# Will this change to a Trainium2 kernel pass its check?

The kernel runs 3 model parts in a row (beit, qwen317, starcoder3) on the 8 cores of one Trainium2 chip. It is written with Tile and Bass and kept as a source tree under src/, which a build step joins into one file. The check builds it, runs it in the instruction-level simulator with the race detector on, and compares the outputs with a reference. The source before the change passes.

## The change

~~~diff
--- a/src/beit/config.py
+++ b/src/beit/config.py
@@ -4,6 +4,6 @@
 EPS = 1e-6
 SCALE = 0.125
 ORDER = (3, 4, 0, 1, 2)
-UNITS = ((3, 1), (4, 1), (0, 3))
-UNIT_OF = (0, 1, 2, 2, 2)
+UNITS = ((3, 1), (4, 1), (0, 2), (2, 1))
+PLACE = ((0, 0), (1, 0), (2, 0), (2, 1), (3, 0))
 
--- a/src/beit/down.py
+++ b/src/beit/down.py
@@ -1,4 +1,4 @@
-from src.beit.config import KH, UNIT_OF
+from src.beit.config import KH, PLACE
 from src.beit.plan import W_DN
 from src.common import groups, parts, stream
 def emit(k, n, g, v, q):
@@ -11,6 +11,6 @@
     groups.tokens(k, [ps[:, 0:512], ps[:, 512:1024]], lambda kt: k["hidT"][:, n % 2, kt, :], lambda kt, h: k["b_wdn"][:, kt, h * 512 : h * 512 + 512], KH)
     sem, value = groups.free(g)
     parts.pack(k, ps, ("mm", g + 1), sem, q)
-    u, at = UNIT_OF[n], max(n - 2, 0) * 128
+    u, at = PLACE[n][0], PLACE[n][1] * 128
     parts.send(k, (sem, value + 2), q, k[f"bs{u}"][:, :, at : at + 128], f"x.s{u}")
 
--- a/src/beit/ln_in.py
+++ b/src/beit/ln_in.py
@@ -39,12 +39,9 @@
 def copy_out(k, i):
     out = k.ps[3][:].bitcast(BF)[:, (i % 2) * 1024 : (i % 2) * 1024 + 1024]
     dst = k["hc"][:, i].rearrange("p k t -> p (k t)")
-    if i % 2:
-        k.act.wait_ge(k.s["l.ev"], i)
-        after(k.act.copy(out=dst, in_=out), k.s["l.pe"], i + 1).then_inc(k.s["l.ev"], 1)
-    else:
-        k.dve.wait_ge(k.s["l.ev"], i)
-        after(k.dve.tensor_copy(out=dst, in_=out), k.s["l.pe"], i + 1).then_inc(k.s["l.ev"], 1)
+    eng, copy = (k.act, k.act.copy) if i == 3 else (k.dve, k.dve.tensor_copy)
+    eng.wait_ge(k.s["l.ev"], i)
+    after(copy(out=dst, in_=out), k.s["l.pe"], i + 1).then_inc(k.s["l.ev"], 1)
 def biases(k):
     pe = k.pe
     pe.wait_ge(k.s["c.gT"], 2)
@@ -60,8 +57,8 @@
     k.dve.wait_ge(k.s["l.fold"], 1)
     k.dve.tensor_scalar(out=k["bqs"][:], in0=k.ps[3][:, 512:513], scalar1=SCALE, scalar2=None, op0=ALU.mult)
     k.dve.tensor_copy(out=k["bcol"][:], in_=k.ps[3][:, 512:515]).then_inc(k.s["l.fold"], 1)
-def fold(k, kt, eng):
+def fold(k, kt):
     w, g = k["b_wqkv"][:, kt, :], k["gT"][:, kt : kt + 1]
-    i = k.act.activation(out=w, in_=w, func=ACTF.Copy, scale=g) if eng is k.act else k.pool.tensor_scalar(out=w, in0=w, scalar1=g, scalar2=None, op0=ALU.mult)
+    i = k.dve.tensor_scalar(out=w, in0=w, scalar1=g, scalar2=None, op0=ALU.mult) if kt < KT // 2 else k.act.activation(out=w, in_=w, func=ACTF.Copy, scale=g)
     after(i, k.s["l.fold"], 2).then_inc(k.s["l.fold"], 1)
 
--- a/src/beit/mid.py
+++ b/src/beit/mid.py
@@ -3,10 +3,10 @@
 from src.common.core import ALU
 from src.common.norms import STEPS
 from src.common.order import after
-from src.common.vectors import BLOCKS, gain
+from src.common.vectors import BEIT, gain
 def prepare(k):
     g = k.pool
-    g.wait_ge(k.s["c.vec"], 16 * BLOCKS)
+    g.wait_ge(k.s["c.vec"], 16 * BEIT)
     g.tensor_tensor(out=k["bl"][:], in0=gain(k, "beit_b_o"), in1=gain(k, "beit_ls_a"), op=ALU.mult).then_inc(k.s["o.pl"], 1)
     g.tensor_tensor(out=k["bm"][:], in0=gain(k, "beit_b_down"), in1=gain(k, "beit_ls_m"), op=ALU.mult).then_inc(k.s["o.pl"], 1)
     g.wait_ge(k.s["c.xo"], 128)
--- a/src/beit/oproj.py
+++ b/src/beit/oproj.py
@@ -1,4 +1,4 @@
-from src.beit.config import UNIT_OF
+from src.beit.config import PLACE
 from src.beit.plan import W_O
 from src.beit.scores import READ
 from src.common import parts, stream
@@ -10,6 +10,6 @@
         i = k.pe.matmul(k.ps[2][:, h * 512 : h * 512 + 512], k["mixT"][:, n % 2, :], k["b_wo"][:, h * 512 : h * 512 + 512], start=True, stop=True)
     i.then_inc(k.s["a.op"], 1)
     parts.pack(k, k.ps[2], ("a.op", n + 1), "r2", n)
-    u, at = UNIT_OF[n], max(n - 2, 0) * 128
+    u, at = PLACE[n][0], PLACE[n][1] * 128
     parts.send(k, ("r2", 2 * (READ + n + 1)), n, k[f"bs{u}"][:, :, at : at + 128], f"x.s{u}")
 
--- a/src/beit/plan.py
+++ b/src/beit/plan.py
@@ -13,12 +13,11 @@
 ]
 FFN = [("fc", (128, 2, KT, 128), BF), ("hid", (128, 2, HID), BF), ("hidT", (128, 2, KH, 128), BF)]
 SEMS = ("c.x0", "c.x1", "c.x2", "c.x3", "c.x4", "c.xo", "c.pb", "l.dv", "l.pl", "l.act", "l.pe", "l.ev", "l.fold", "q.pe", "a.sc", "a.mx", "a.av", "a.dv", "a.t1", "a.me", "a.op", "o.pl")
-FAR = tuple(f"x.s{n}" for n in range(3)) + tuple(f"x.g{n}" for n in range(3)) + ("x.y0",)
+FAR = tuple(f"x.s{n}" for n in range(4)) + tuple(f"x.g{n}" for n in range(4)) + ("x.y0",)
 def place(k):
     arena.place(k, WEIGHTS, arena.WA, arena.WB)
-    for n, (_, tiles) in enumerate(UNITS):
-        arena.place(k, [(f"fr{n}", (128, 8, tiles * 128), BF)], arena.AGX + 2 * n * arena.KIB, arena.RSX)
-        arena.place(k, [(f"bs{n}", (128, 8, tiles * 128), BF)], arena.RSX + 2 * n * arena.KIB, arena.PART)
+    for name, at, limit in (("fr", arena.AGX, arena.RSX), ("bs", arena.RSX, arena.PART)):
+        arena.place(k, [(f"{name}{n}", (128, 8, tiles * 128), BF) for n, (_, tiles) in enumerate(UNITS)], at, limit)
     arena.place(k, FIRST + ATTEND, arena.WD, arena.OWN)
     arena.place(k, FFN, arena.LIVE, arena.END)
 def loads(k):
--- a/src/beit/qkv.py
+++ b/src/beit/qkv.py
@@ -16,12 +16,11 @@
     last = TILES - 1 if not odd else TILES - 2
     sel, w = slice(odd, TILES, 2), (TILES - odd + 1) // 2
     src = lambda n: k.ps[n][:, odd * 512 : odd * 512 + w * 128].rearrange("p (i t) -> p i t", t=128)
-    for h in range(2):
-        e = slice(h * DH, h * DH + DH)
-        i = k.act.activation(out=k["qz"][e, h, sel, :], in_=src(0)[e], func=ACTF.Identity, bias=k["bqs"][e, :], scale=SCALE)
-        after(i, k.s["q.pe"], last + 1)
-    i.then_inc(k.s["r0"], 1)
+    i = k.act.activation(out=k["qz"][0:DH, 0, sel, :], in_=src(0)[0:DH], func=ACTF.Identity, bias=k["bqs"][0:DH, :], scale=SCALE)
+    after(i, k.s["q.pe"], last + 1).then_inc(k.s["r0"], 1)
+    i = k.dve.tensor_scalar(out=k["qz"][DH:128, 1, sel, :], in0=src(0)[DH:128], scalar1=SCALE, scalar2=k["bqs"][DH:128, :], op0=ALU.mult, op1=ALU.add)
+    after(i, k.s["q.pe"], last + 1).then_inc(k.s["r0"], 1)
     i = k.dve.tensor_scalar(out=k["kT"][:, sel, :], in0=src(1), scalar1=k["bcol"][:, 1:2], scalar2=None, op0=ALU.add)
-    after(i, k.s["q.pe"], last + 1).then_inc(k.s["r1"], 1)
-    after(k.act.copy(out=k["v"][:, sel, :], in_=src(2)), k.s["q.pe"], last + 1).then_inc(k.s["r2"], 1)
+    after(i, k.s["q.pe"], last + 1).then_inc(k.s["r1"], 2)
+    after(k.act.copy(out=k["v"][:, sel, :], in_=src(2)), k.s["q.pe"], last + 1).then_inc(k.s["r2"], 2)
 
--- a/src/beit/scores.py
+++ b/src/beit/scores.py
@@ -2,7 +2,7 @@
 from src.common.consts import FILLED
 from src.common.core import ACTF, ALU, AX
 from src.common.order import after
-READ = 1
+READ = 2
 def matmul(k, n, head):
     pe, ps, i = k.pe, k.ps[head], ORDER[n]
     pe.wait_ge(k.s[f"r{head}"], 2 * (READ + n))
--- a/src/beit/up.py
+++ b/src/beit/up.py
@@ -1,26 +1,27 @@
-from src.beit.config import HID, KH, KT, UNIT_OF
+from src.beit.config import HID, KH, KT, PLACE
 from src.beit.plan import W_UP
 from src.common import groups, stream, turn, unfold
 from src.common.core import ACTF
 from src.common.order import after
-def emit(k, n, g):
+def emit(k, n, g, w):
     if n >= 2:
         k.dve.wait_ge(k.s["mm"], UP_GROUP[n - 2] + 1)
-    at = max(n - 2, 0) * 128
-    unfold.emit(k, k["fc"][:, n % 2], k[f"fr{UNIT_OF[n]}"][:, :, at : at + 128], KT, f"x.g{UNIT_OF[n]}", 16)
+    (u, place), slot = PLACE[n], n % 2
+    at = place * 128
+    unfold.emit(k, k["fc"][:, slot], k[f"fr{u}"][:, :, at : at + 128], KT, f"x.g{u}", 16)
     groups.begin(k, g)
     out = groups.pair(k, g)[:, 0:HID]
     if n == 0:
         k.pe.wait_ge(k.s["c.row2"], 32)
     groups.add_row(k, out, k["row_beit_b_up"][:])
-    k.pe.wait_ge(k.s["uf"], n + 1)
+    k.pe.wait_ge(k.s["uf"], w + 1)
     before = (lambda kt: [stream.need(k, W_UP[kt // 4 * 2 + c]) for c in range(2)]) if n == 0 else None
-    groups.tokens(k, [out], lambda kt: k["fc"][:, n % 2, kt, :], lambda kt, _: k["b_wup"][:, kt, :], KT, False, before)
+    groups.tokens(k, [out], lambda kt: k["fc"][:, slot, kt, :], lambda kt, _: k["b_wup"][:, kt, :], KT, False, before)
     sem, value = groups.free(g)
     after(k.act.activation(out=k["hid"][:, n % 2, :], in_=out, func=ACTF.Gelu_apprx_tanh), k.s["mm"], g + 1).then_inc(k.s[sem], 2)
 def turn_hidden(k, n, g, v):
     sem, value = groups.free(g)
     k.pe.wait_ge(k.s[sem], value + 2)
     turn.emit(k, v, k["hidT"][:, n % 2].rearrange("p b t -> p (b t)"), k["hid"][:, n % 2, :], KH)
-UP_GROUP = (0, 1, 4, 5, 7)
+UP_GROUP = (0, 2, 4, 5, 16)
 
--- a/src/common/arena.py
+++ b/src/common/arena.py
@@ -2,7 +2,7 @@
 from src.common.core import BF, F32
 KIB = 1024
 CONST = 16512
-WA = CONST + 18 * KIB
+WA = CONST + 17 * KIB
 WB = WA + 24 * KIB
 WC = WB + 24 * KIB
 WD = WC + 12 * KIB
@@ -10,8 +10,8 @@
 AGX = OWN + 15 * KIB
 RSX = AGX + 18 * KIB
 PART = RSX + 16 * KIB
-LIVE = PART + 8 * KIB
-END = CONST + 207 * KIB
+LIVE = PART + 10 * KIB
+END = CONST + 207 * KIB + 512
 def size(shape, dtype):
     n = 4 if dtype == F32 else 2
     for d in shape[1:]:
--- a/src/common/consts.py
+++ b/src/common/consts.py
@@ -4,7 +4,7 @@
 SEMS = ("c.dve", "c.pool")
 TABLE = [
     ("ident", (128, 128), BF), ("anti", (128, 128), BF), ("mask", (128, 128), BF), ("same", (128, 16), F32), ("mean8", (128, 128), F32),
-    ("ones", (1, 512), BF), ("mhalf", (128, 4), F32), ("warm", (128, 512), BF),
+    ("ones", (1, 512), BF), ("mhalf", (128, 4), F32), ("warm", (128, 512), BF), ("tiny", (128, 8), F32),
 ]
 FILLED = 8
 def emit(k):
@@ -23,6 +23,8 @@
     after(v.tensor_reduce(out=k["same"][:], in_=ident, axis=AX.X, op=ALU.add), k.s["c.pool"], 1).then_inc(dv, 1)
     wide = k["same"][:].unsqueeze(1).to_broadcast([128, 8, 16])
     after(v.tensor_scalar(out=k["mean8"][:].rearrange("p (c t) -> p c t", t=16), in0=wide, scalar1=0.125, scalar2=None, op0=ALU.mult), dv, FILLED + 1).then_inc(dv, 1)
+def table(k, func):
+    k.act.activation(out=k["tiny"][:, 0:1], in_=k["mhalf"][:, 0:1], func=func)
 def busy(k, count, out):
     for _ in range(count):
         k.pe.matmul(out, k["warm"][:, 0:128], k["warm"][:], start=True, stop=True, skip_group_check=True)
--- a/src/common/groups.py
+++ b/src/common/groups.py
@@ -1,5 +1,5 @@
 from src.common.order import RING, after
-USED = 6
+USED = 7
 def pair(k, g):
     return k.ps[g % 3]
 def free(g):
--- a/src/common/order.py
+++ b/src/common/order.py
@@ -1,6 +1,6 @@
 GE = "sem-ge"
 RING = ("r0", "r1", "r2")
-PARTS = 4
+PARTS = 5
 SHARED = RING + ("mm", "tp", "tb", "uf", "ow.pe", "ow.dv", "ow.pl") + tuple(f"ls{n}" for n in range(PARTS)) + ("hs0", "hs1")
 def alloc(k, names):
     for n in names:
--- a/src/common/stream.py
+++ b/src/common/stream.py
@@ -2,12 +2,12 @@
 def alloc(k):
     for r in range(RING):
         k.s[f"w{r}"] = k.tc.alloc_semaphore(f"w{r}")
-def issue(k, first, loads):
+def issue(k, first, loads, depth):
     for n, (dst, src, guard) in enumerate(loads):
         load = first + n
         sem = k.s[f"w{load % RING}"]
-        if load >= RING:
-            k.sp.wait_ge(sem, 16 * (load // RING))
+        if load >= depth:
+            k.sp.wait_ge(k.s[f"w{(load - depth) % RING}"], 16 * ((load - depth) // RING + 1))
         for name, value in guard or ():
             k.sp.wait_ge(k.s[name], value)
         k.sp.dma_start(out=dst, in_=src).then_inc(sem, 16)
--- a/src/common/vectors.py
+++ b/src/common/vectors.py
@@ -3,12 +3,12 @@
     ("beit_b_o", 1), ("beit_ls_a", 1), ("beit_g_m", 1), ("beit_b_m", 1), ("beit_b_down", 1), ("beit_ls_m", 1),
     ("qwen317_g_a", 2), ("qwen317_g_m", 2), ("starcoder3_g_m", 3), ("starcoder3_b_m", 3), ("starcoder3_b_down", 3),
 ]
-BLOCKS = sum(h for _, h in VECS)
-WIDTH = 128 * BLOCKS
+WIDTH = 128 * sum(h for _, h in VECS)
+BEIT, LATER = 6, 13
 COLS = ("beit_g_a", "beit_b_a")
 ROWS = [("beit_b_q", 128), ("beit_b_k", 128), ("beit_b_v", 128), ("beit_b_up", 512), ("starcoder3_b_up", 768)]
 TABLE = [("gains", (128, WIDTH), BF), ("gab", (8, 256), BF), ("gT", (128, 8), F32), ("gqk", (128, 256), BF)] + [("row_" + n, (1, w), BF) for n, w in ROWS]
-SEMS = ("c.ga", "c.vec", "c.row", "c.row2", "c.pe", "c.gT", "c.gqk")
+SEMS = ("c.ga", "c.vec", "c.vec2", "c.row", "c.row2", "c.pe", "c.gT", "c.gqk")
 def at(name):
     start = 0
     for n, h in VECS:
@@ -22,13 +22,15 @@
 def load_columns(k, queue):
     for n, name in enumerate(COLS):
         queue.dma_start(out=k["gab"][:, n * 128 : n * 128 + 128], in_=k.ins[name].rearrange("(c j) -> c j", c=8)).then_inc(k.s["c.ga"], 16)
-def load_gains(k, queue):
+def load_gains(k, queue, layer, sem):
     for name, h in VECS:
-        start, _ = at(name)
-        src = k.ins[name].rearrange("(h c j) -> h c j", h=h, c=8)
-        for n in range(h):
-            wide = src[n].unsqueeze(1).to_broadcast([8, 16, 128])
-            queue.dma_start(out=k["gains"][:, start + n * 128 : start + n * 128 + 128], in_=wide).then_inc(k.s["c.vec"], 16)
+        if name.startswith(layer):
+            start, _ = at(name)
+            src = k.ins[name].rearrange("(h c j) -> h c j", h=h, c=8)
+            for n in range(h):
+                wide = src[n].unsqueeze(1).to_broadcast([8, 16, 128])
+                queue.dma_start(out=k["gains"][:, start + n * 128 : start + n * 128 + 128], in_=wide).then_inc(k.s[sem], 16)
+def load_head_gains(k, queue):
     for n, name in enumerate(("qwen317_g_qn", "qwen317_g_kn")):
         wide = k.ins[name].rearrange("(o d) -> o d", o=1).to_broadcast([128, 128])
         queue.dma_start(out=k["gqk"][:, n * 128 : n * 128 + 128], in_=wide).then_inc(k.s["c.gqk"], 16)
--- a/src/qwen317/gate_up.py
+++ b/src/qwen317/gate_up.py
@@ -21,5 +21,5 @@
     sem, value = groups.free(g)
     k.pe.wait_ge(k.s[sem], value + 2)
     turn.emit(k, v, k["qhidT"][:, j, half * 3 : half * 3 + 3, :].rearrange("p b t -> p (b t)"), k["qhid"][:, half, :], 3)
-QKV_GROUP = (8, 9)
+QKV_GROUP = (6, 8)
 
--- a/src/qwen317/ln_in.py
+++ b/src/qwen317/ln_in.py
@@ -1,7 +1,10 @@
 from src.common import exchange, norms
 from src.common.norms import STEPS
+from src.common.vectors import LATER
 from src.qwen317.config import EPS
 def stats(k, j, u):
+    if j == 0:
+        k.dve.wait_ge(k.s["c.vec2"], 16 * LATER)
     norms.rms_stats(k, u, k["y0"][:, 3 + j, :], 128)
 def mean(k, j, u):
     norms.rms_mean(k, u, EPS)
--- a/src/qwen317/plan.py
+++ b/src/qwen317/plan.py
@@ -17,7 +17,7 @@
     arena.place(k, [("q_wg", (128, KT, HID), BF), ("q_wu", (128, KT, HID), BF)], arena.WD, arena.OWN)
     arena.place(k, [("q_wdn", (128, KH, 2048), BF)], arena.WA, arena.WB)
     at = arena.place(k, FFN, arena.LIVE + 8 * arena.KIB, arena.END)
-    arena.place(k, [("qsil", (128, 2, HALF), F32)], at, arena.END)
+    arena.place(k, [("qsil", (128, 2, HALF), BF)], at, arena.END)
     arena.place(k, [("qp", (128, CHUNKS, HEADS, 256), BF)], arena.RSX + 14 * arena.KIB, arena.PART)
     arena.place(k, [(f"qr{j}", (128, 8, 256), BF) for j in range(CHUNKS)], arena.AGX + 10 * arena.KIB, arena.RSX)
     for j, at in ((0, 0), (1, 10)):
--- a/src/schedule.py
+++ b/src/schedule.py
@@ -1,6 +1,7 @@
 from src import setup
 from src.beit import down, ln_in, mid, mix, oproj, out, plan as beit, qkv, scores, up
 from src.common import arena, consts, order, stream, vectors
+from src.common.core import ACTF
 from src.qwen317 import down as q_down, gate_up, ln_in as q_in, mid as q_mid, mix as q_mix, oproj as q_oproj, out as q_out
 from src.qwen317 import plan as qwen, qkv as q_qkv, scores as q_scores, tables
 from src.starcoder3 import down as s_down, ln_in as s_in, out as s_out, plan as star, up as s_up
@@ -27,10 +28,10 @@
     k.pool.sem_inc(k.s["d." + name], 1)
 def body(k):
     first = setup.first_loads(k)
+    first = stream.issue(k, first, beit.loads(k)[4:] + qwen.loads(k), 4)
     setup.later_loads(k)
-    first = stream.issue(k, first, beit.loads(k)[4:] + qwen.loads(k))
-    first = stream.issue(k, first, qwen.loads_ffn(k, {0: [("a.op", 5), ("x.g1", 16)], 6: [("x.q1", 16)], 24: [("mm", 17), ("x.qf1", 16)]}))
-    stream.issue(k, first, star.loads(k, {0: [("mm", 20)], 18: [("mm", 26)]}))
+    first = stream.issue(k, first, qwen.loads_ffn(k, {0: [("a.op", 5)], 24: [("mm", 18)]}), 2)
+    stream.issue(k, first, star.loads(k, {0: [("mm", 20)], 18: [("mm", 26)]}), 4)
     consts.emit(k)
     beit_qkv(k)
     mid.prepare(k)
@@ -41,33 +42,34 @@
     qwen_ffn(k)
     star_layer(k)
     collected(k, "y2c1", "x.y2c1", 3)
-    for name, count in [("ys", 15), ("hs0", SENDS[0]), ("hs1", SENDS[1])] + [(f"ls{n}", 6) for n in range(4)]:
+    for name, count in [("ys", 15), ("hs0", SENDS[0]), ("hs1", SENDS[1])] + [(f"ls{n}", 24 // 5 + (n < 24 % 5)) for n in range(5)]:
         k.pool.wait_ge(k.s[name], 16 * count)
-SENDS = (5, 4)
+SENDS = (5, 5)
 def beit_qkv(k):
     k.pe.wait_ge(k.s["c.dve"], 1)
-    consts.busy(k, 12, k.ps[2][:, 512:1024])
+    consts.busy(k, 22, k.ps[2][:, 512:1024])
     vectors.columns(k)
-    ln_in.stats(k, 0)
+    consts.means(k)
+    for i in range(2):
+        ln_in.stats(k, i)
+        ln_in.normalize(k, i)
     ln_in.biases(k)
-    ln_in.stats(k, 1)
-    for i in range(2):
-        ln_in.normalize(k, i)
-        for kt in range(2):
-            ln_in.fold(k, 4 * i + 2 * kt, k.act)
-            ln_in.fold(k, 4 * i + 2 * kt + 1, k.pool)
+    for kt in range(8):
+        ln_in.fold(k, kt)
     ln_in.turn(k, 0)
     ln_in.copy_out(k, 0)
     ln_in.turn(k, 1)
     ln_in.copy_out(k, 1)
-    qkv.matmul(k, 0)
     for i in range(2, 5):
         ln_in.stats(k, i)
         ln_in.normalize(k, i)
+        qkv.matmul(k, i - 2)
         ln_in.turn(k, i)
-        ln_in.copy_out(k, i)
-        qkv.matmul(k, i - 1)
-    consts.means(k)
+        if i == 2:
+            ln_in.copy_out(k, 2)
+    ln_in.copy_out(k, 3)
+    ln_in.copy_out(k, 4)
+    qkv.matmul(k, 3)
     qkv.copy_out(k, 1)
     qkv.matmul(k, 4)
     qkv.copy_out(k, 0)
@@ -82,85 +84,94 @@
             mix.flip(k, n - 1)
         if n < 4:
             scores.soft(k, n + 1, 0)
+        if n == 3:
+            mid.mean(k, 0, 0)
         mix.turn_head(k, n, 0)
-        if n == 3:
-            mid.total(k, 0, 0)
-        if n == 4:
-            mid.gather(k, 0, 0, 0)
         if n:
             oproj.emit(k, n - 1)
+        if n == 4:
+            mid.mean(k, 1, 1)
         mix.turn_head(k, n, 1)
         if n < 4:
             scores.matmul(k, n + 1, 1)
             scores.soft(k, n + 1, 1)
+        if n == 2:
+            mid.total(k, 0, 0)
         if n == 3:
-            mid.mean(k, 0, 0)
-        if n == 4:
+            mid.gather(k, 0, 0, 0)
+        mix.emit(k, n)
+        if n == 3:
             mid.total(k, 1, 1)
-        mix.emit(k, n)
-    mid.mean(k, 1, 1)
+    consts.table(k, ACTF.Gelu_apprx_tanh)
+    mid.gather(k, 1, 1, 0)
+def beit_ffn(k):
+    up.emit(k, 0, 0, 0)
     mix.flip(k, 4)
     oproj.emit(k, 4)
-    mid.gather(k, 1, 1, 0)
-def beit_ffn(k):
+    up.turn_hidden(k, 0, 0, 10)
     mid.total(k, 2, 2)
-    up.emit(k, 0, 0)
+    down.emit(k, 0, 1, 10, 5)
+    up.emit(k, 1, 2, 1)
     mid.mean(k, 2, 2)
-    up.emit(k, 1, 1)
+    up.turn_hidden(k, 1, 2, 11)
     mid.gather(k, 2, 2, 1)
-    up.turn_hidden(k, 0, 0, 10)
-    down.emit(k, 0, 2, 10, 5)
-    up.turn_hidden(k, 1, 1, 11)
     down.emit(k, 1, 3, 11, 6)
-    up.emit(k, 2, 4)
-    up.emit(k, 3, 5)
     hand_over(k, 0, 3)
-    up.turn_hidden(k, 2, 4, 12)
     q_in.mean(k, 0, 3)
-    down.emit(k, 2, 6, 12, 7)
+    up.emit(k, 2, 4, 2)
     q_in.gather(k, 0, 3, 1)
     hand_over(k, 1, 4)
-    up.turn_hidden(k, 3, 5, 13)
-    up.emit(k, 4, 7)
+    up.emit(k, 3, 5, 3)
     q_in.mean(k, 1, 4)
+    up.turn_hidden(k, 2, 4, 12)
 def hand_over(k, j, u):
     out.total(k, j, u, True)
     out.collect(k, j, u)
     q_in.stats(k, j, u)
 def qwen_attention(k):
-    q_qkv.matmul(k, 0, 8, 5)
+    q_qkv.matmul(k, 0, 6, 4)
     q_in.gather(k, 1, 4, 2)
-    q_qkv.rotate(k, 0, 8)
+    q_qkv.rotate(k, 0, 6)
+    down.emit(k, 2, 7, 12, 7)
     q_qkv.scale(k, 0)
-    up.turn_hidden(k, 4, 7, 14)
-    q_qkv.matmul(k, 1, 9, 6)
-    q_qkv.turn_rows(k, 0, 15)
-    q_scores.matmul(k, 0, 10, 15)
-    q_qkv.rotate(k, 1, 9)
-    q_scores.exp(k, 0, 10)
-    down.emit(k, 3, 11, 13, 8)
-    q_mix.divide(k, 0, 10)
+    up.turn_hidden(k, 3, 5, 13)
+    q_qkv.turn_rows(k, 0, 14)
+    q_qkv.matmul(k, 1, 8, 5)
+    q_scores.matmul(k, 0, 9, 14)
+    q_qkv.rotate(k, 1, 8)
+    q_scores.exp(k, 0, 9)
+    mid.total(k, 3, 5)
+    q_mix.divide(k, 0, 9)
+    q_mix.emit(k, 0, 15, 10)
     q_qkv.scale(k, 1)
-    q_mix.emit(k, 0, 16, 12)
-    q_qkv.turn_rows(k, 1, 17)
-    q_scores.matmul(k, 1, 13, 17)
+    q_oproj.emit(k, 0, 0, 10, 11, 8)
+    mid.mean(k, 3, 5)
+    q_oproj.emit(k, 0, 1, 10, 12, 9)
+    q_qkv.turn_rows(k, 1, 16)
+    q_scores.matmul(k, 1, 13, 16)
     q_scores.exp(k, 1, 13)
-    q_oproj.emit(k, 0, 0, 12, 14, 9)
-    q_oproj.emit(k, 0, 1, 12, 15, 10)
+    mid.gather(k, 3, 5, 2)
+    down.emit(k, 3, 14, 13, 10)
     q_mix.divide(k, 1, 13)
-    down.emit(k, 4, 16, 14, 11)
-    q_mix.emit(k, 1, 18, 17)
-    q_oproj.emit(k, 1, 0, 17, 18, 12)
-    q_oproj.emit(k, 1, 1, 17, 19, 13)
-    for j, (u, sends) in enumerate(((5, 2), (6, 3))):
-        q_mid.total(k, j, u)
-        q_mid.mean(k, j, u)
-        q_mid.gather(k, j, u, sends)
+    q_mix.emit(k, 1, 17, 15)
+    up.emit(k, 4, 16, 6)
+    q_oproj.emit(k, 1, 0, 15, 17, 11)
+    q_oproj.emit(k, 1, 1, 15, 18, 12)
+    consts.table(k, ACTF.Silu)
+    q_mid.total(k, 0, 6)
+    q_mid.mean(k, 0, 6)
+    up.turn_hidden(k, 4, 16, 18)
+    q_mid.gather(k, 0, 6, 3)
+    down.emit(k, 4, 19, 18, 13)
+    gate_up.rows(k, 0)
+    q_mid.total(k, 1, 7)
+    q_mid.mean(k, 1, 7)
+    q_mid.gather(k, 1, 7, 3)
 def qwen_ffn(k):
-    gate_up.rows(k, 0)
     gate_up.emit(k, 0, 0, 20, 7)
-    out.total(k, 2, 7, False)
-    out.collect(k, 2, 7)
+    for n in (2, 3):
+        out.total(k, n, n + 6, False)
+        out.collect(k, n, n + 6)
     gate_up.emit(k, 0, 1, 21, 7)
     gate_up.rows(k, 1)
     gate_up.turn_hidden(k, 0, 0, 20, 19)
@@ -170,36 +181,36 @@
     q_down.emit(k, 0, 1, 24, 20, 15)
     gate_up.turn_hidden(k, 1, 0, 22, 21)
     gate_up.emit(k, 1, 1, 25, 8)
-    q_out.total(k, 0, 8)
-    q_out.collect(k, 0, 8)
-    s_in.stats(k, 0, 8)
+    q_out.total(k, 0, 10)
+    q_out.collect(k, 0, 10)
+    s_in.stats(k, 0, 10)
     gate_up.turn_hidden(k, 1, 1, 25, 22)
     collected(k, "y0", "x.y0", 5)
-    s_in.mean(k, 0, 8)
+    s_in.mean(k, 0, 10)
     q_down.emit(k, 1, 0, 26, 22, 16)
-    s_in.gather(k, 0, 8, 4)
+    s_in.gather(k, 0, 10, 4)
     q_down.emit(k, 1, 1, 27, 22, 17)
 def star_layer(k):
     s_up.rows(k, 0)
     s_up.emit(k, 0, 28, 9)
-    q_out.total(k, 1, 9)
-    q_out.collect(k, 1, 9)
-    s_in.stats(k, 1, 9)
+    q_out.total(k, 1, 11)
+    q_out.collect(k, 1, 11)
+    s_in.stats(k, 1, 11)
     s_up.turn_hidden(k, 0, 0, 28, 23)
-    s_in.mean(k, 1, 9)
+    s_in.mean(k, 1, 11)
     s_up.turn_hidden(k, 0, 1, 28, 24)
-    s_in.gather(k, 1, 9, 3)
+    s_in.gather(k, 1, 11, 4)
     s_down.emit(k, 0, 0, 29, 24, 18)
     s_down.emit(k, 0, 1, 30, 24, 19)
     s_down.emit(k, 0, 2, 31, 24, 20)
     s_up.rows(k, 1)
     s_up.emit(k, 1, 32, 10)
     collected(k, "y1", "x.y1", 4)
-    s_out.emit(k, 0, 10)
+    s_out.emit(k, 0, 12)
     s_up.turn_hidden(k, 1, 0, 32, 25)
     s_up.turn_hidden(k, 1, 1, 32, 26)
     for h in range(3):
         s_down.emit(k, 1, h, 33 + h, 26, 21 + h)
     collected(k, "y2c0", "x.y2c0", 3)
-    s_out.emit(k, 1, 11)
+    s_out.emit(k, 1, 13)
 
--- a/src/setup.py
+++ b/src/setup.py
@@ -23,17 +23,21 @@
     vectors.load_rows(k, k.act, QKV_ROWS, "c.row")
     ln_in.load(k, k.sp, (0, 1))
     weights = beit.loads(k)
-    first = stream.issue(k, 0, weights[0:3])
+    first = stream.issue(k, 0, weights[0:3], 6)
     ln_in.load(k, k.sp, (2, 3, 4))
     row = k.ins["beit_pos_bias"]
     for head in range(2):
         src = bass.AP(tensor=row, offset=head * 1279, ap=[[1, 128], [1, 1152]])
         k.sp.dma_start(out=k["pb"][:, head, :], in_=src).then_inc(k.s["c.pb"], 16)
-    return stream.issue(k, first, weights[3:4])
-def later_loads(k):
-    vectors.load_gains(k, k.sp)
+    first = stream.issue(k, first, weights[3:4], 6)
+    vectors.load_gains(k, k.sp, "beit", "c.vec")
     ln_in.load_owned(k, k.sp)
     vectors.load_rows(k, k.sp, [n for n, _ in vectors.ROWS if n not in QKV_ROWS], "c.row2")
+    return first
+def later_loads(k):
+    vectors.load_head_gains(k, k.sp)
     tables.load(k, k.sp)
+    for layer in ("qwen317", "starcoder3"):
+        vectors.load_gains(k, k.sp, layer, "c.vec2")
 QKV_ROWS = ("beit_b_q", "beit_b_k", "beit_b_v")
 
~~~

## Review

The diff rewrites copy_out and fold in src/beit/ln_in.py and reorders their calls in beit_qkv, so c.gT, l.fold, l.ev and l.pe may be counted in another order. This read is to find out who increments and waits on these semaphores, and which PSUM columns of ps[3] the turn, biases and copy_out use.

~~~text
$ cat -n src/beit/ln_in.py | sed -n '1,70p'
1	import concourse.bass as bass
2	from src.beit.config import EPS, KT, SCALE, TILES
3	from src.beit.plan import W_QKV
4	from src.common import stream
5	from src.common.core import ACTF, ALU, BF
6	from src.common.order import after
7	def load(k, queue, tiles):
8	    for i in tiles:
9	        queue.dma_start(out=k["x"][:, i, :], in_=k.ins["beit_x"][i * 128 : i * 128 + 128, :]).then_inc(k.s[f"c.x{i}"], 16)
10	def load_owned(k, queue):
11	    pid = queue.partition_id()
12	    x = k.ins["beit_x"].rearrange("(i t) (c j) -> c t i j", i=TILES, c=8)
13	    for c in range(8):
14	        queue.dma_start(out=k["xo"][c * 16 : c * 16 + 16, :, :], in_=x[c, bass.ds(pid * 16, 16), :, :]).then_inc(k.s["c.xo"], 16)
15	def stats(k, i):
16	    v, g, dv, pl, d = k.dve, k.pool, k.s["l.dv"], k.s["l.pl"], 4 * i
17	    st = k["st12"][:, i % 2, :]
18	    for n in range(2):
19	        after(v.bn_stats(out=st[:, n * 6 : n * 6 + 6], in_=k["x"][:, i, n * 512 : n * 512 + 512]), k.s[f"c.x{i}"], 16).then_inc(dv, 1)
20	    after(v.bn_aggr(out=k["mv2"][:, i, :], in_=st), dv, d + 2).then_inc(dv, 1)
21	    after(v.tensor_scalar(out=k["ve1"][:, i : i + 1], in0=k["mv2"][:, i, 1:2], scalar1=EPS, scalar2=None, op0=ALU.add), dv, d + 3).then_inc(dv, 1)
22	    nm, rs = k["nm1"][:, i : i + 1], k["rs1"][:, i : i + 1]
23	    after(g.tensor_scalar(out=nm, in0=k["mv2"][:, i, 0:1], scalar1=-1.0, scalar2=None, op0=ALU.mult), dv, d + 3).then_inc(pl, 1)
24	    after(g.tensor_tensor(out=rs, in0=k["ve1"][:, i : i + 1], in1=k["mhalf"][:, 0:1], op=ALU.pow), dv, d + 4).then_inc(pl, 1)
25	    after(g.tensor_tensor(out=nm, in0=nm, in1=rs, op=ALU.mult), pl, 3 * i + 2).then_inc(pl, 1)
26	def normalize(k, i):
27	    if i >= 2:
28	        k.act.wait_ge(k.s["l.pe"], i - 1)
29	    a = k.act.activation(out=k["xn"][:, i % 2, :], in_=k["x"][:, i, :], func=ACTF.Identity, bias=k["nm1"][:, i : i + 1], scale=k["rs1"][:, i : i + 1])
30	    after(a, k.s["l.pl"], 3 * i + 3).then_inc(k.s["l.act"], 1)
31	def turn(k, i):
32	    k.pe.wait_ge(k.s["l.act"], i + 1)
33	    if i >= 2:
34	        k.pe.wait_ge(k.s["l.ev"], i - 1)
35	    out = k.ps[3][:].bitcast(BF)[:, (i % 2) * 1024 : (i % 2) * 1024 + 1024]
36	    for kt in range(KT):
37	        t = k.pe.transpose(out[:, kt * 128 : kt * 128 + 128], k["xn"][:, i % 2, kt * 128 : kt * 128 + 128], k["ident"][:])
38	    t.then_inc(k.s["l.pe"], 1)
39	def copy_out(k, i):
40	    out = k.ps[3][:].bitcast(BF)[:, (i % 2) * 1024 : (i % 2) * 1024 + 1024]
41	    dst = k["hc"][:, i].rearrange("p k t -> p (k t)")
42	    if i % 2:
43	        k.act.wait_ge(k.s["l.ev"], i)
44	        after(k.act.copy(out=dst, in_=out), k.s["l.pe"], i + 1).then_inc(k.s["l.ev"], 1)
45	    else:
46	        k.dve.wait_ge(k.s["l.ev"], i)
47	        after(k.dve.tensor_copy(out=dst, in_=out), k.s["l.pe"], i + 1).then_inc(k.s["l.ev"], 1)
48	def biases(k):
49	    pe = k.pe
50	    pe.wait_ge(k.s["c.gT"], 2)
51	    for load in W_QKV:
52	        stream.need(k, load)
53	    pe.wait_ge(k.s["c.row"], 48)
54	    for n, row in enumerate(("row_beit_b_q", "row_beit_b_k", "row_beit_b_v")):
55	        out = k.ps[3][:, 512 + n : 513 + n]
56	        for kt in range(KT):
57	            pe.matmul(out, k["b_wqkv"][:, kt, n * 128 : n * 128 + 128], k["bT"][:, kt : kt + 1], start=kt == 0, stop=False, skip_group_check=True)
58	        i = pe.matmul(out, k[row][:], k["ones"][:, 0:1], start=False, stop=True, skip_group_check=True)
59	    i.then_inc(k.s["l.fold"], 1)
60	    k.dve.wait_ge(k.s["l.fold"], 1)
61	    k.dve.tensor_scalar(out=k["bqs"][:], in0=k.ps[3][:, 512:513], scalar1=SCALE, scalar2=None, op0=ALU.mult)
62	    k.dve.tensor_copy(out=k["bcol"][:], in_=k.ps[3][:, 512:515]).then_inc(k.s["l.fold"], 1)
63	def fold(k, kt, eng):
64	    w, g = k["b_wqkv"][:, kt, :], k["gT"][:, kt : kt + 1]
65	    i = k.act.activation(out=w, in_=w, func=ACTF.Copy, scale=g) if eng is k.act else k.pool.tensor_scalar(out=w, in0=w, scalar1=g, scalar2=None, op0=ALU.mult)
66	    after(i, k.s["l.fold"], 2).then_inc(k.s["l.fold"], 1)
~~~

Lines 20-66 show l.dv and l.pl counted by stats, l.act by normalize, l.pe by turn, l.ev by copy_out, l.fold by biases and fold. turn(1) writes the ps[3] half holding columns 512:515 that DVE reads at 61-62; turn line 32 waits on l.act alone for tile 1. The diff puts normalize(1) before the folds that wait for l.fold 2. Hazards: that read, l.fold counts, moved stream depth, arena, ring counts, unit collectives. Which other lines touch l.fold, l.act, l.ev, or allocate ps?

~~~text
$ grep -rnE 'l\.fold|l\.act|l\.ev|l\.pe|c\.gT|\.ps = |k\.ps\b.*(alloc|psum)|psum|def after|race' src
src/common/arena.py:27:    k.ps = [k.nc.alloc_psum_tensor(f"pair{p}", [128, 1024], F32) for p in range(4)]
src/common/core.py:14:        self.ps = []
src/common/order.py:14:def after(inst, sem, value):
src/common/vectors.py:11:SEMS = ("c.ga", "c.vec", "c.row", "c.row2", "c.pe", "c.gT", "c.gqk")
src/common/vectors.py:47:    k.dve.tensor_copy(out=k["gT"][:], in_=out[:, 0:8]).then_inc(k.s["c.gT"], 1)
src/common/vectors.py:48:    k.dve.tensor_copy(out=k["bT"][:], in_=out[:, 8:16]).then_inc(k.s["c.gT"], 1)
src/beit/mix.py:20:    after(v.reciprocal(out=k["rcp"][:, n % 2, :], in_=k["psum"][:, n % 2, :]), k.s["r1"], done(n)).then_inc(dv, 1)
src/beit/plan.py:12:    ("psum", (128, 2, HEADS), F32), ("rcp", (128, 2, HEADS), F32), ("mixn", (128, 2, 128), BF), ("mixT", (128, 2, 128), BF), ("nmax", (128, 2, HEADS), F32), ("p", (128, 2, HEADS, T), BF),
src/beit/plan.py:15:SEMS = ("c.x0", "c.x1", "c.x2", "c.x3", "c.x4", "c.xo", "c.pb", "l.dv", "l.pl", "l.act", "l.pe", "l.ev", "l.fold", "q.pe", "a.sc", "a.mx", "a.av", "a.dv", "a.t1", "a.me", "a.op", "o.pl")
src/beit/ln_in.py:28:        k.act.wait_ge(k.s["l.pe"], i - 1)
src/beit/ln_in.py:30:    after(a, k.s["l.pl"], 3 * i + 3).then_inc(k.s["l.act"], 1)
src/beit/ln_in.py:32:    k.pe.wait_ge(k.s["l.act"], i + 1)
src/beit/ln_in.py:34:        k.pe.wait_ge(k.s["l.ev"], i - 1)
src/beit/ln_in.py:38:    t.then_inc(k.s["l.pe"], 1)
src/beit/ln_in.py:43:        k.act.wait_ge(k.s["l.ev"], i)
src/beit/ln_in.py:44:        after(k.act.copy(out=dst, in_=out), k.s["l.pe"], i + 1).then_inc(k.s["l.ev"], 1)
src/beit/ln_in.py:46:        k.dve.wait_ge(k.s["l.ev"], i)
src/beit/ln_in.py:47:        after(k.dve.tensor_copy(out=dst, in_=out), k.s["l.pe"], i + 1).then_inc(k.s["l.ev"], 1)
src/beit/ln_in.py:50:    pe.wait_ge(k.s["c.gT"], 2)
src/beit/ln_in.py:59:    i.then_inc(k.s["l.fold"], 1)
src/beit/ln_in.py:60:    k.dve.wait_ge(k.s["l.fold"], 1)
src/beit/ln_in.py:62:    k.dve.tensor_copy(out=k["bcol"][:], in_=k.ps[3][:, 512:515]).then_inc(k.s["l.fold"], 1)
src/beit/ln_in.py:66:    after(i, k.s["l.fold"], 2).then_inc(k.s["l.fold"], 1)
src/beit/scores.py:23:    i = k.act.activation(out=k["p"][:, n % 2, head, :], in_=k.ps[head][:, 0:T], func=ACTF.Exp, bias=m, scale=1.0, accum_out=k["psum"][:, n % 2, head : head + 1])
src/beit/qkv.py:6:    pe.wait_ge(k.s["l.ev"], i + 1)
src/beit/qkv.py:8:        pe.wait_ge(k.s["l.fold"], 2 + KT)
~~~

The grep answered: l.fold rises in ln_in.py 59, 62, 66 and qkv.py 8 waits for it; ps is four raw PSUM pairs of 1024 F32 (arena.py 27). ps[3] columns 512:515 lie in the half that turn(1) writes. Next from the diff's arena hunk: do the moved WA, LIVE and END and the new PART size keep regions inside their limits, and who asserts?

~~~text
$ cat -n src/common/arena.py | sed -n '1,50p'
1	from concourse import mybir
2	from src.common.core import BF, F32
3	KIB = 1024
4	CONST = 16512
5	WA = CONST + 18 * KIB
6	WB = WA + 24 * KIB
7	WC = WB + 24 * KIB
8	WD = WC + 12 * KIB
9	OWN = WD + 48 * KIB
10	AGX = OWN + 15 * KIB
11	RSX = AGX + 18 * KIB
12	PART = RSX + 16 * KIB
13	LIVE = PART + 8 * KIB
14	END = CONST + 207 * KIB
15	def size(shape, dtype):
16	    n = 4 if dtype == F32 else 2
17	    for d in shape[1:]:
18	        n *= d
19	    return n
20	def place(k, table, at, limit):
21	    for name, shape, dtype in table:
22	        k.t[name] = k.nc.alloc_sbuf_tensor_at(name, list(shape), dtype, offset=at)
23	        at += -(-size(shape, dtype) // 32) * 32
24	        assert at <= limit, (name, at, limit)
25	    return at
26	def banks(k):
27	    k.ps = [k.nc.alloc_psum_tensor(f"pair{p}", [128, 1024], F32) for p in range(4)]
28	def turn_bank(k, n):
29	    return k.ps[3][:].bitcast(BF)[:, 0:n]
30	def own_bank(k, a, b):
31	    return k.ps[3][:, 512 + a : 512 + b]
32	def own_rows(k, a, b):
33	    return k.ps[3][:].bitcast(BF)[:, 1024 + a : 1024 + b]
34	def slab(nc):
35	    return nc.sbuf_tensor("arena", [128, END - CONST], mybir.dt.uint8)
~~~

From the same hunk and the plan.py hunk: bs units start at RSX and fr units at AGX, and new lists place four units. This read is to find what the beit plan places in WD, LIVE, AGX and RSX, with sizes, and whether the four units fit their limits.

~~~text
$ cat -n src/beit/plan.py | sed -n '1,40p'
1	from src.beit.config import HEADS, HID, KH, KT, T, TILES, UNITS
2	from src.common import arena, stream
3	from src.common.core import BF, F32
4	WEIGHTS = [("b_wqkv", (128, KT, 384), BF), ("b_wo", (128, 1024), BF), ("b_wup", (128, KT, HID), BF), ("b_wdn", (128, KH, 1024), BF)]
5	OWNED = [("xo", (128, TILES, 128), BF), ("xb", (128, TILES, 128), F32), ("y0", (128, TILES, 128), BF), ("bl", (128, 128), F32), ("bm", (128, 128), F32)]
6	FIRST = [
7	    ("x", (128, TILES, 1024), BF), ("xn", (128, 2, 1024), BF), ("hc", (128, TILES, KT, 128), BF), ("st12", (128, 2, 12), F32), ("mv2", (128, TILES, 2), F32),
8	    ("ve1", (128, TILES), F32), ("rs1", (128, TILES), F32), ("nm1", (128, TILES), F32), ("bT", (128, 8), BF), ("bcol", (128, 3), F32), ("bqs", (128, 1), F32),
9	]
10	ATTEND = [
11	    ("v", (128, TILES, 128), BF), ("qz", (128, HEADS, TILES, 128), BF), ("kT", (128, TILES, 128), BF), ("pb", (128, HEADS, 1152), BF), ("pt", (128, HEADS, T), BF),
12	    ("psum", (128, 2, HEADS), F32), ("rcp", (128, 2, HEADS), F32), ("mixn", (128, 2, 128), BF), ("mixT", (128, 2, 128), BF), ("nmax", (128, 2, HEADS), F32), ("p", (128, 2, HEADS, T), BF),
13	]
14	FFN = [("fc", (128, 2, KT, 128), BF), ("hid", (128, 2, HID), BF), ("hidT", (128, 2, KH, 128), BF)]
15	SEMS = ("c.x0", "c.x1", "c.x2", "c.x3", "c.x4", "c.xo", "c.pb", "l.dv", "l.pl", "l.act", "l.pe", "l.ev", "l.fold", "q.pe", "a.sc", "a.mx", "a.av", "a.dv", "a.t1", "a.me", "a.op", "o.pl")
16	FAR = tuple(f"x.s{n}" for n in range(3)) + tuple(f"x.g{n}" for n in range(3)) + ("x.y0",)
17	def place(k):
18	    arena.place(k, WEIGHTS, arena.WA, arena.WB)
19	    for n, (_, tiles) in enumerate(UNITS):
20	        arena.place(k, [(f"fr{n}", (128, 8, tiles * 128), BF)], arena.AGX + 2 * n * arena.KIB, arena.RSX)
21	        arena.place(k, [(f"bs{n}", (128, 8, tiles * 128), BF)], arena.RSX + 2 * n * arena.KIB, arena.PART)
22	    arena.place(k, FIRST + ATTEND, arena.WD, arena.OWN)
23	    arena.place(k, FFN, arena.LIVE, arena.END)
24	def loads(k):
25	    i, out = k.ins, []
26	    for n, name in enumerate(("q", "k", "v")):
27	        out.append((k["b_wqkv"][:, :, n * 128 : n * 128 + 128], i["beit_w_" + name].rearrange("(k p) n -> p k n", p=128), None))
28	    out.append((k["b_wo"][:], i["beit_w_o"][:, :], None))
29	    up, down = i["beit_w_up"].rearrange("(k p) n -> p k n", p=128), i["beit_w_down"].rearrange("(k p) n -> p k n", p=128)
30	    return out + stream.blocks(k["b_wup"], up, KT, 4, HID) + stream.blocks(k["b_wdn"], down, KH, KH, 1024)
31	W_QKV, W_O, W_UP, W_DN, W_END = range(0, 3), 3, range(4, 8), range(8, 12), 12
~~~

Arena.place asserts each end against its limit (line 24), and beit/plan.py gives four units 10 KiB as before. Still open from the diff: whether CONST to WA (now 17 KiB), PART to LIVE (10 KiB) and LIVE to END hold their contents. Which lines place tables in these regions, and what are they called with?

~~~text
$ grep -rnE 'arena\.(place|CONST|WA|PART|LIVE|slab|size)|^(TABLE|FFN|FIRST|OWNED|EARLY|WEIGHTS|SLOTS) = |^ *\(?\[?\("[a-z0-9_]+", \(' src
src/starcoder3/plan.py:6:    arena.place(k, [("s_wup", (128, KT, HID), BF)], arena.WB, arena.WD)
src/starcoder3/plan.py:7:    arena.place(k, [("s_wdn", (128, 6, 3072), BF)], arena.WD, arena.OWN)
src/starcoder3/plan.py:8:    arena.place(k, [(f"sr{j}", (128, 8, 384), BF) for j in range(CHUNKS)], arena.AGX, arena.RSX)
src/starcoder3/plan.py:9:    arena.place(k, [(f"ss{j}", (128, 8, 384), BF) for j in range(CHUNKS)], arena.RSX + 4 * arena.KIB, arena.PART)
src/starcoder3/plan.py:10:    arena.place(k, [(f"sc{j}", (128, KT, 128), BF) for j in range(CHUNKS)], arena.LIVE, arena.LIVE + 12 * arena.KIB)
src/starcoder3/plan.py:11:    arena.place(k, [(f"y2g{j}", (128, D), BF) for j in range(CHUNKS)], arena.LIVE, arena.LIVE + 12 * arena.KIB)
src/starcoder3/plan.py:12:    arena.place(k, [("y2", (128, CHUNKS, 384), BF), ("shid", (128, CHUNKS, 2, 384), BF)], arena.WA, arena.WB)
src/qwen317/plan.py:5:OWNED = [("qx2", (128, CHUNKS, 256), F32), ("y1", (128, CHUNKS, 256), BF)]
src/qwen317/plan.py:7:    ("qraw", (128, CHUNKS, 512), BF), ("qa", (128, CHUNKS, 384), BF), ("qb", (128, CHUNKS, 384), BF), ("qrow", (128, CHUNKS, 384), BF), ("qkT", (128, CHUNKS, 3, 128), BF),
src/qwen317/plan.py:8:    ("qpt", (128, 512), BF), ("qmixT", (128, 2, 256), BF),
src/qwen317/plan.py:9:    ("qsq", (128, 3, 128), BF), ("qsum", (128, CHUNKS, 2), F32), ("qrc", (128, CHUNKS, 2), F32), ("qss", (128, CHUNKS, 4), F32), ("qrs", (128, CHUNKS, 4), F32), ("qsc", (128, CHUNKS, 2), F32), ("qnm", (128, CHUNKS, 2), F32), ("qbi", (128, CHUNKS, 2), F32),
src/qwen317/plan.py:11:FFN = [("qc0", (128, KT, 128), BF), ("qc1", (128, KT, 128), BF), ("qhid", (128, 2, HALF), BF), ("qhidT", (128, 2, KH, 128), BF)]
src/qwen317/plan.py:15:    arena.place(k, ATTEND, arena.WC, arena.WD)
src/qwen317/plan.py:16:    arena.place(k, [("q_wqkv", (128, KT, 512), BF), ("q_wo", (128, HEADS, 2048), BF)], arena.WB, arena.WC)
src/qwen317/plan.py:17:    arena.place(k, [("q_wg", (128, KT, HID), BF), ("q_wu", (128, KT, HID), BF)], arena.WD, arena.OWN)
src/qwen317/plan.py:18:    arena.place(k, [("q_wdn", (128, KH, 2048), BF)], arena.WA, arena.WB)
src/qwen317/plan.py:19:    at = arena.place(k, FFN, arena.LIVE + 8 * arena.KIB, arena.END)
src/qwen317/plan.py:20:    arena.place(k, [("qsil", (128, 2, HALF), F32)], at, arena.END)
src/qwen317/plan.py:21:    arena.place(k, [("qp", (128, CHUNKS, HEADS, 256), BF)], arena.RSX + 14 * arena.KIB, arena.PART)
src/qwen317/plan.py:22:    arena.place(k, [(f"qr{j}", (128, 8, 256), BF) for j in range(CHUNKS)], arena.AGX + 10 * arena.KIB, arena.RSX)
src/qwen317/plan.py:24:        arena.place(k, [(f"qs{j}", (128, 8, 256), BF)], arena.RSX + at * arena.KIB, arena.PART)
src/schedule.py:9:    with arena.slab(nc):
src/common/parts.py:4:TABLE = [("part", (128, PARTS, 1024), BF)]
src/common/consts.py:5:TABLE = [
src/common/consts.py:6:    ("ident", (128, 128), BF), ("anti", (128, 128), BF), ("mask", (128, 128), BF), ("same", (128, 16), F32), ("mean8", (128, 128), F32),
src/common/consts.py:7:    ("ones", (1, 512), BF), ("mhalf", (128, 4), F32), ("warm", (128, 512), BF),
src/common/vectors.py:10:TABLE = [("gains", (128, WIDTH), BF), ("gab", (8, 256), BF), ("gT", (128, 8), F32), ("gqk", (128, 256), BF)] + [("row_" + n, (1, w), BF) for n, w in ROWS]
src/common/norms.py:6:TABLE = [("st6", (128, 3, 18), F32), ("mv", (128, 3, 2), F32), ("sq", (128, 3), F32), ("ms", (128, 6), F32), ("mm", (128, 6), F32), ("ve", (128, 3), F32),
src/common/norms.py:7:         ("rstd", (128, 3), F32), ("xa", (128, 384), F32), ("rows", (128, 384), BF), ("tmp", (128, 384), F32), ("hs", (128, 2, 384), BF)]
src/beit/plan.py:4:WEIGHTS = [("b_wqkv", (128, KT, 384), BF), ("b_wo", (128, 1024), BF), ("b_wup", (128, KT, HID), BF), ("b_wdn", (128, KH, 1024), BF)]
src/beit/plan.py:5:OWNED = [("xo", (128, TILES, 128), BF), ("xb", (128, TILES, 128), F32), ("y0", (128, TILES, 128), BF), ("bl", (128, 128), F32), ("bm", (128, 128), F32)]
src/beit/plan.py:6:FIRST = [
src/beit/plan.py:7:    ("x", (128, TILES, 1024), BF), ("xn", (128, 2, 1024), BF), ("hc", (128, TILES, KT, 128), BF), ("st12", (128, 2, 12), F32), ("mv2", (128, TILES, 2), F32),
src/beit/plan.py:8:    ("ve1", (128, TILES), F32), ("rs1", (128, TILES), F32), ("nm1", (128, TILES), F32), ("bT", (128, 8), BF), ("bcol", (128, 3), F32), ("bqs", (128, 1), F32),
src/beit/plan.py:11:    ("v", (128, TILES, 128), BF), ("qz", (128, HEADS, TILES, 128), BF), ("kT", (128, TILES, 128), BF), ("pb", (128, HEADS, 1152), BF), ("pt", (128, HEADS, T), BF),
src/beit/plan.py:12:    ("psum", (128, 2, HEADS), F32), ("rcp", (128, 2, HEADS), F32), ("mixn", (128, 2, 128), BF), ("mixT", (128, 2, 128), BF), ("nmax", (128, 2, HEADS), F32), ("p", (128, 2, HEADS, T), BF),
src/beit/plan.py:14:FFN = [("fc", (128, 2, KT, 128), BF), ("hid", (128, 2, HID), BF), ("hidT", (128, 2, KH, 128), BF)]
src/beit/plan.py:18:    arena.place(k, WEIGHTS, arena.WA, arena.WB)
src/beit/plan.py:20:        arena.place(k, [(f"fr{n}", (128, 8, tiles * 128), BF)], arena.AGX + 2 * n * arena.KIB, arena.RSX)
src/beit/plan.py:21:        arena.place(k, [(f"bs{n}", (128, 8, tiles * 128), BF)], arena.RSX + 2 * n * arena.KIB, arena.PART)
(45 lines in all)
~~~

The grep (45 lines in all, 40 printed) showed part in common/parts.py 4, norms tables at norms.py 6-7, and users of LIVE, but not the placing of the constants. From the setup.py hunk: this read is to find which tables lie between CONST and WA, PART and LIVE, and OWN and AGX, and in which order the loads, gains and semaphores are set up.

~~~text
$ cat -n src/setup.py | sed -n '1,45p'
1	import concourse.bass as bass
2	from src.beit import ln_in, plan as beit
3	from src.common import arena, consts, norms, order, parts, stream, vectors
4	from src.common.core import BF
5	from src.qwen317 import plan as qwen, tables
6	from src.starcoder3 import plan as star
7	def place(k):
8	    at = arena.place(k, consts.TABLE + vectors.TABLE + qwen.TABLES, arena.CONST, arena.WA)
9	    arena.place(k, beit.OWNED + qwen.OWNED + norms.TABLE, arena.OWN, arena.AGX)
10	    arena.place(k, parts.TABLE, arena.PART, arena.LIVE)
11	    beit.place(k)
12	    qwen.place(k)
13	    star.place(k)
14	    arena.banks(k)
15	    for name, tokens, width in (("y0", 640, 1024), ("y1", 256, 2048)):
16	        k.dram[name] = k.nc.dram_tensor(name + "_rows", [tokens, width], BF)
17	def semaphores(k):
18	    order.alloc_far(k, beit.FAR + qwen.FAR + star.FAR)
19	    order.alloc(k, order.SHARED + consts.SEMS + vectors.SEMS + beit.SEMS + qwen.SEMS + ("ys", "d.y0", "d.y1", "d.y2c0", "d.y2c1", "d.end"))
20	    stream.alloc(k)
21	def first_loads(k):
22	    vectors.load_columns(k, k.act)
23	    vectors.load_rows(k, k.act, QKV_ROWS, "c.row")
24	    ln_in.load(k, k.sp, (0, 1))
25	    weights = beit.loads(k)
26	    first = stream.issue(k, 0, weights[0:3])
27	    ln_in.load(k, k.sp, (2, 3, 4))
28	    row = k.ins["beit_pos_bias"]
29	    for head in range(2):
30	        src = bass.AP(tensor=row, offset=head * 1279, ap=[[1, 128], [1, 1152]])
31	        k.sp.dma_start(out=k["pb"][:, head, :], in_=src).then_inc(k.s["c.pb"], 16)
32	    return stream.issue(k, first, weights[3:4])
33	def later_loads(k):
34	    vectors.load_gains(k, k.sp)
35	    ln_in.load_owned(k, k.sp)
36	    vectors.load_rows(k, k.sp, [n for n, _ in vectors.ROWS if n not in QKV_ROWS], "c.row2")
37	    tables.load(k, k.sp)
38	QKV_ROWS = ("beit_b_q", "beit_b_k", "beit_b_v")
~~~

Lines 8-11 place consts, vectors and qwen.TABLES from CONST to WA, the owned rows to AGX, and five parts (10 KiB) from PART to LIVE. What is the size of qwen.TABLES, and do qc, qhid, qhidT and a BF16 qsil fit from LIVE + 8 KiB to END, which is now 23.5 KiB above LIVE?

~~~text
$ cat -n src/qwen317/plan.py | sed -n '1,50p'
1	from src.common import arena, stream
2	from src.common.core import BF, F32
3	from src.qwen317.config import CHUNKS, D, HALF, HEADS, HID, KH, KT
4	TABLES = [("cos", (128, CHUNKS, 64), BF), ("sin", (128, CHUNKS, 64), BF), ("rot1", (128, CHUNKS, 384), BF), ("rot2", (128, CHUNKS, 384), BF)]
5	OWNED = [("qx2", (128, CHUNKS, 256), F32), ("y1", (128, CHUNKS, 256), BF)]
6	ATTEND = [
7	    ("qraw", (128, CHUNKS, 512), BF), ("qa", (128, CHUNKS, 384), BF), ("qb", (128, CHUNKS, 384), BF), ("qrow", (128, CHUNKS, 384), BF), ("qkT", (128, CHUNKS, 3, 128), BF),
8	    ("qpt", (128, 512), BF), ("qmixT", (128, 2, 256), BF),
9	    ("qsq", (128, 3, 128), BF), ("qsum", (128, CHUNKS, 2), F32), ("qrc", (128, CHUNKS, 2), F32), ("qss", (128, CHUNKS, 4), F32), ("qrs", (128, CHUNKS, 4), F32), ("qsc", (128, CHUNKS, 2), F32), ("qnm", (128, CHUNKS, 2), F32), ("qbi", (128, CHUNKS, 2), F32),
10	]
11	FFN = [("qc0", (128, KT, 128), BF), ("qc1", (128, KT, 128), BF), ("qhid", (128, 2, HALF), BF), ("qhidT", (128, 2, KH, 128), BF)]
12	SEMS = ("n.cs", "n.rot", "n.act", "n.dv", "n.pl", "n.ex", "n.pn")
13	FAR = ("x.q0", "x.q1", "x.qs0", "x.qs1", "x.qf0", "x.qf1", "x.y1")
14	def place(k):
15	    arena.place(k, ATTEND, arena.WC, arena.WD)
16	    arena.place(k, [("q_wqkv", (128, KT, 512), BF), ("q_wo", (128, HEADS, 2048), BF)], arena.WB, arena.WC)
17	    arena.place(k, [("q_wg", (128, KT, HID), BF), ("q_wu", (128, KT, HID), BF)], arena.WD, arena.OWN)
18	    arena.place(k, [("q_wdn", (128, KH, 2048), BF)], arena.WA, arena.WB)
19	    at = arena.place(k, FFN, arena.LIVE + 8 * arena.KIB, arena.END)
20	    arena.place(k, [("qsil", (128, 2, HALF), F32)], at, arena.END)
21	    arena.place(k, [("qp", (128, CHUNKS, HEADS, 256), BF)], arena.RSX + 14 * arena.KIB, arena.PART)
22	    arena.place(k, [(f"qr{j}", (128, 8, 256), BF) for j in range(CHUNKS)], arena.AGX + 10 * arena.KIB, arena.RSX)
23	    for j, at in ((0, 0), (1, 10)):
24	        arena.place(k, [(f"qs{j}", (128, 8, 256), BF)], arena.RSX + at * arena.KIB, arena.PART)
25	def loads(k):
26	    out = []
27	    for name, w, at, step in (("q", 256, 0, 4), ("k", 128, 256, 8), ("v", 128, 384, 8)):
28	        out += stream.blocks(k["q_wqkv"][:, :, at : at + w], weight(k, name), KT, step, w)
29	    return out + stream.blocks(k["q_wo"], weight(k, "o"), HEADS, HEADS, D, 512)
30	def loads_ffn(k, guards):
31	    gate, up = (stream.blocks(k[dst], weight(k, name), KT, 4, HID) for dst, name in (("q_wg", "gate"), ("q_wu", "up")))
32	    both = [x for n in range(0, len(gate), 3) for x in gate[n : n + 3] + up[n : n + 3]]
33	    return stream.guarded(both + stream.blocks(k["q_wdn"], weight(k, "down"), KH, KH, D), guards)
34	def weight(k, name):
35	    return k.ins["qwen317_w_" + name].rearrange("(k p) n -> p k n", p=128)
36	W_QKV, W_O, W_GU, W_DN, W_END = range(12, 20), range(20, 24), range(24, 48), range(48, 56), 56
~~~

qwen.TABLES is 256+256+1536+1536 = 3584 bytes, and line 18 places q_wdn from WA to WB, over b_wdn, and line 33 loads it from load 24 of loads_ffn onward. KT, HID and HALF were not printed, so the FFN fit stays open. New guard for load 24 is mm 18, yet down.emit(4) reads b_wdn in group 19. What do stream.blocks, guarded and issue do with guards and depth, so that q_wdn could write early?

~~~text
$ cat -n src/common/stream.py | sed -n '1,50p'
1	RING = 6
2	def alloc(k):
3	    for r in range(RING):
4	        k.s[f"w{r}"] = k.tc.alloc_semaphore(f"w{r}")
5	def issue(k, first, loads):
6	    for n, (dst, src, guard) in enumerate(loads):
7	        load = first + n
8	        sem = k.s[f"w{load % RING}"]
9	        if load >= RING:
10	            k.sp.wait_ge(sem, 16 * (load // RING))
11	        for name, value in guard or ():
12	            k.sp.wait_ge(k.s[name], value)
13	        k.sp.dma_start(out=dst, in_=src).then_inc(sem, 16)
14	    return first + len(loads)
15	def blocks(dst, src, kt, step, width, cut=256):
16	    return [(dst[:, a : a + step, c : min(c + cut, width)], src[:, a : a + step, c : min(c + cut, width)], None) for a in range(0, kt, step) for c in range(0, width, cut)]
17	def guarded(loads, guards):
18	    return [(dst, src, guards.get(n)) for n, (dst, src, _) in enumerate(loads)]
19	def need(k, load):
20	    k.pe.wait_ge(k.s[f"w{load % RING}"], 16 * (load // RING + 1))
~~~

Lines 5-18 show guards waited by SP before one load, later loads in queue order, so mm 18 is the only guard on mm before the first q_wdn block; SP also waits there for a w ring semaphore (lines 9-10). From the "mm" guard in the schedule.py hunk: who increments mm, and does anything else count it or read b_wdn, so that mm 18 could already imply down.emit(4)?

~~~text
$ grep -rnE '"mm"\]|\("mm"|b_wdn|q_wdn|def (begin|free|tokens|add_row|pair)|USED' src
src/starcoder3/down.py:14:    parts.pack(k, ps, ("mm", g + 1), sem, q)
src/starcoder3/up.py:19:        after(k.act.activation(out=k["shid"][:, j, n, :], in_=out, func=ACTF.Gelu_apprx_tanh), k.s["mm"], g + 1).then_inc(k.s[sem], 1)
src/qwen317/down.py:12:                  lambda kt, n: k["q_wdn"][:, kt, h * 1024 + n * 512 : h * 1024 + n * 512 + 512], KH)
src/qwen317/down.py:14:    parts.pack(k, ps, ("mm", g + 1), sem, q)
src/qwen317/mix.py:28:    i.then_inc(k.s["mm"], 1)
src/qwen317/mix.py:30:    after(k.dve.tensor_copy(out=k["qmixT"][:, j, :], in_=ps[:, 0:256]), k.s["mm"], g + 1).then_inc(k.s[sem], 2)
src/qwen317/plan.py:18:    arena.place(k, [("q_wdn", (128, KH, 2048), BF)], arena.WA, arena.WB)
src/qwen317/plan.py:33:    return stream.guarded(both + stream.blocks(k["q_wdn"], weight(k, "down"), KH, KH, D), guards)
src/qwen317/scores.py:14:    i.then_inc(k.s["mm"], 1)
src/qwen317/scores.py:16:    after(k.dve.tensor_reduce(out=k["qnm"][:, j, :], in_=s, axis=AX.X, op=ALU.max, negate=True), k.s["mm"], g + 1).then_inc(k.s["n.ex"], 1)
src/qwen317/qkv.py:20:    after(k.act.copy(out=raw, in_=ps[:, 0:512]), k.s["mm"], g + 1).then_inc(act, 1)
src/qwen317/gate_up.py:7:    k.dve.wait_ge(k.s["mm"], QKV_GROUP[j] + 1)
src/qwen317/gate_up.py:17:    after(k.act.activation(out=k["qsil"][:, half, :], in_=ps[:, 0:HALF], func=ACTF.Silu), k.s["mm"], g + 1).then_inc(k.s[sem], 1)
src/qwen317/oproj.py:15:    parts.pack(k, ps, ("mm", g + 1), sem, q)
src/schedule.py:32:    first = stream.issue(k, first, qwen.loads_ffn(k, {0: [("a.op", 5), ("x.g1", 16)], 6: [("x.q1", 16)], 24: [("mm", 17), ("x.qf1", 16)]}))
src/schedule.py:33:    stream.issue(k, first, star.loads(k, {0: [("mm", 20)], 18: [("mm", 26)]}))
src/common/groups.py:2:USED = 6
src/common/groups.py:3:def pair(k, g):
src/common/groups.py:5:def free(g):
src/common/groups.py:6:    return RING[g % 3], 2 * (USED + g // 3)
src/common/groups.py:7:def begin(k, g):
src/common/groups.py:10:def tokens(k, outs, lhs, rhs, kt, first=True, before=None):
src/common/groups.py:16:    last.then_inc(k.s["mm"], 1)
src/common/groups.py:17:def add_row(k, out, row):
src/common/order.py:4:SHARED = RING + ("mm", "tp", "tb", "uf", "ow.pe", "ow.dv", "ow.pl") + tuple(f"ls{n}" for n in range(PARTS)) + ("hs0", "hs1")
src/common/norms.py:6:TABLE = [("st6", (128, 3, 18), F32), ("mv", (128, 3, 2), F32), ("sq", (128, 3), F32), ("ms", (128, 6), F32), ("mm", (128, 6), F32), ("ve", (128, 3), F32),
src/common/norms.py:30:    ps, mm = arena.own_bank(k, STATS, STATS + 2 * n), k["mm"]
src/common/norms.py:46:            i = v.scalar_tensor_tensor(out=k["xa"][:, r * w + at * 128 : r * w + at * 128 + 128], in0=x[:, h * 128 : h * 128 + 128], scalar=k["mm"][:, r : r + 1],
src/beit/down.py:11:    groups.tokens(k, [ps[:, 0:512], ps[:, 512:1024]], lambda kt: k["hidT"][:, n % 2, kt, :], lambda kt, h: k["b_wdn"][:, kt, h * 512 : h * 512 + 512], KH)
src/beit/down.py:13:    parts.pack(k, ps, ("mm", g + 1), sem, q)
src/beit/plan.py:4:WEIGHTS = [("b_wqkv", (128, KT, 384), BF), ("b_wo", (128, 1024), BF), ("b_wup", (128, KT, HID), BF), ("b_wdn", (128, KH, 1024), BF)]
src/beit/plan.py:30:    return out + stream.blocks(k["b_wup"], up, KT, 4, HID) + stream.blocks(k["b_wdn"], down, KH, KH, 1024)
src/beit/up.py:8:        k.dve.wait_ge(k.s["mm"], UP_GROUP[n - 2] + 1)
src/beit/up.py:20:    after(k.act.activation(out=k["hid"][:, n % 2, :], in_=out, func=ACTF.Gelu_apprx_tanh), k.s["mm"], g + 1).then_inc(k.s[sem], 2)
~~~

groups.py 16, qwen317/mix.py 28 and scores.py 14 raise mm once per group; beit/down.py 11 is the reader of b_wdn, so mm 18 leaves group 19 outstanding. qkv.py 20 has a copy waiting mm g+1. Both suspected overlaps, turn(1) on the bias columns and q_wdn on b_wdn, depend on how accesses are ordered: by what rule does the library's race detector flag them?

~~~text
$ grep -rnE '[Rr]ace.?(detect|condition|check)|detect_race|happens.before|vector.clock' lib/concourse
(library or docs, not printed)
~~~

The grep did not show the flagging rule. From the hunk renumbering unit arguments u: two out.total calls (u 8 and 9) now run without a mean. Does any ow.pe, ow.dv or ow.pl count depend on u so that the run could block first?

~~~text
$ cat -n src/common/norms.py | sed -n '1,68p'
1	from src.common import arena
2	from src.common.core import ALU, BF, CORES, F32
3	from src.common.order import after
4	from src.common.vectors import gain
5	STEPS = 12
6	TABLE = [("st6", (128, 3, 18), F32), ("mv", (128, 3, 2), F32), ("sq", (128, 3), F32), ("ms", (128, 6), F32), ("mm", (128, 6), F32), ("ve", (128, 3), F32),
7	         ("rstd", (128, 3), F32), ("xa", (128, 384), F32), ("rows", (128, 384), BF), ("tmp", (128, 384), F32), ("hs", (128, 2, 384), BF)]
8	STATS = 384
9	def total(k, u, slots, w, recv, pieces, steps=1):
10	    k.pe.wait_ge(k.s["ow.dv"], STEPS * u)
11	    k.pe.wait_ge(k.s[recv], 16 * pieces)
12	    for r in range(CORES):
13	        i = k.pe.matmul(arena.own_bank(k, 0, w), k["ident"][:], slots[:, r, :], start=r == 0, stop=r == CORES - 1)
14	    i.then_inc(k.s["ow.pe"], steps)
15	def ln_stats(k, u, rows, blocks):
16	    v, dv, d, n = k.dve, k.s["ow.dv"], STEPS * u, len(rows)
17	    for r, x in enumerate(rows):
18	        for at, h in enumerate(blocks):
19	            i = after(v.bn_stats(out=k["st6"][:, r, at * 6 : at * 6 + 6], in_=x[:, h * 128 : h * 128 + 128]), dv, d + 2)
20	    i.then_inc(dv, 1)
21	    for r in range(n):
22	        i = after(v.bn_aggr(out=k["mv"][:, r, :], in_=k["st6"][:, r, 0 : 6 * len(blocks)]), dv, d + 3)
23	    i.then_inc(dv, 1)
24	    mean, var = k["mv"][:, 0:n, 0], k["mv"][:, 0:n, 1]
25	    after(v.tensor_tensor(out=k["sq"][:, 0:n], in0=mean, in1=mean, op=ALU.mult), dv, d + 4).then_inc(dv, 1)
26	    v.tensor_copy(out=k["ms"][:, 0:n], in_=mean)
27	    after(v.tensor_tensor(out=k["ms"][:, n : 2 * n], in0=k["sq"][:, 0:n], in1=var, op=ALU.add), dv, d + 5).then_inc(dv, 1)
28	def ln_mean(k, u, n, eps):
29	    v, dv, d = k.dve, k.s["ow.dv"], STEPS * u
30	    ps, mm = arena.own_bank(k, STATS, STATS + 2 * n), k["mm"]
31	    k.pe.wait_ge(dv, d + 6)
32	    k.pe.matmul(ps, k["mean8"][:], k["ms"][:, 0 : 2 * n], start=True, stop=True).then_inc(k.s["ow.pe"], 1)
33	    after(v.tensor_copy(out=mm[:, 0 : 2 * n], in_=ps), k.s["ow.pe"], 3 * u + 2).then_inc(dv, 1)
34	    after(v.tensor_tensor(out=k["sq"][:, 0:n], in0=mm[:, 0:n], in1=mm[:, 0:n], op=ALU.mult), dv, d + 7).then_inc(dv, 1)
35	    i = v.scalar_tensor_tensor(out=k["ve"][:, 0:n], in0=mm[:, n : 2 * n], scalar=eps, in1=k["sq"][:, 0:n], op0=ALU.add, op1=ALU.subtract)
36	    after(i, dv, d + 8).then_inc(dv, 1)
37	    power(k, u, n)
38	def power(k, u, n):
39	    i = k.pool.tensor_tensor(out=k["rstd"][:, 0:n], in0=k["ve"][:, 0:n], in1=k["mhalf"][:, 0:n], op=ALU.pow)
40	    after(i, k.s["ow.dv"], STEPS * u + 9).then_inc(k.s["ow.pl"], 1)
41	def ln_rows(k, u, rows, blocks, g, b):
42	    v, dv, w = k.dve, k.s["ow.dv"], 128 * len(blocks)
43	    for r, x in enumerate(rows):
44	        for at, h in enumerate(blocks):
45	            c = slice(at * 128, at * 128 + 128)
46	            i = v.scalar_tensor_tensor(out=k["xa"][:, r * w + at * 128 : r * w + at * 128 + 128], in0=x[:, h * 128 : h * 128 + 128], scalar=k["mm"][:, r : r + 1],
47	                                       in1=gain(k, g)[:, c], op0=ALU.subtract, op1=ALU.mult)
48	    i.then_inc(dv, 1)
49	    v.wait_ge(k.s["ow.pl"], u + 1)
50	    for r in range(len(rows)):
51	        c = slice(r * w, r * w + w)
52	        i = v.scalar_tensor_tensor(out=k["rows"][:, c], in0=k["xa"][:, c], scalar=k["rstd"][:, r : r + 1], in1=gain(k, b), op0=ALU.mult, op1=ALU.add)
53	        after(i, dv, STEPS * u + 10)
54	    i.then_inc(dv, 1)
55	def rms_stats(k, u, x, w):
56	    i = k.dve.scalar_tensor_tensor(out=k["tmp"][:, 0:w], in0=x, scalar=1.0 / w, in1=x, op0=ALU.mult, op1=ALU.mult, accum_out=k["ms"][:, 0:1])
57	    after(i, k.s["ow.dv"], STEPS * u + 2).then_inc(k.s["ow.dv"], 4)
58	def rms_mean(k, u, eps):
59	    ps = arena.own_bank(k, STATS, STATS + 1)
60	    k.pe.wait_ge(k.s["ow.dv"], STEPS * u + 6)
61	    k.pe.matmul(ps, k["mean8"][:], k["ms"][:, 0:1], start=True, stop=True).then_inc(k.s["ow.pe"], 1)
62	    i = k.dve.tensor_scalar(out=k["ve"][:, 0:1], in0=ps, scalar1=eps, scalar2=None, op0=ALU.add)
63	    after(i, k.s["ow.pe"], 3 * u + 2).then_inc(k.s["ow.dv"], 3)
64	    power(k, u, 1)
65	def rms_rows(k, u, x, blocks, g):
66	    k.dve.wait_ge(k.s["ow.pl"], u + 1)
67	    for at, h in enumerate(blocks):
68	        c = slice(at * 128, at * 128 + 128)
~~~

total waits ow.dv 12u (line 10), the mean lines wait ow.pe 3u+2 (33, 63) and the rows lines ow.pl u+1 (49, 66), so these waits count on 12, 3 and 1 per u for ow.dv, ow.pe and ow.pl. Whether the two totals with no mean do that is not shown here. src.beit.out, imported in schedule.py, holds out.total and collect: does the False case pad ow.pe, ow.dv and ow.pl for u 8 and 9?

~~~text
$ cat -n src/beit/out.py | sed -n '1,45p'
1	from src.beit.config import UNITS
2	from src.beit.mid import tiles_of
3	from src.common import exchange, norms
4	from src.common.core import ALU
5	from src.common.norms import STEPS
6	from src.common.order import after
7	from src.common.vectors import gain
8	def total(k, n, u, norm):
9	    v, dv, tiles = k.dve, k.s["ow.dv"], UNITS[n][1]
10	    w = 128 * tiles
11	    norms.total(k, u, k[f"bs{n}"], w, f"x.s{n}", 2 * tiles, 1 if norm else 3)
12	    tmp, ps = (t.rearrange("p (i j) -> p i j", i=tiles) for t in (k["tmp"][:, 0:w], k.ps[3][:, 512 : 512 + w]))
13	    ls = gain(k, "beit_ls_m").unsqueeze(1).to_broadcast([128, tiles, 128])
14	    after(v.tensor_tensor(out=tmp, in0=ps, in1=ls, op=ALU.mult), k.s["ow.pe"], 3 * u + (1 if norm else 3)).then_inc(dv, 1)
15	    v.wait_ge(k.s["o.pl"], 4 + n)
16	    i = v.tensor_tensor(out=tiles_of(k, "y0", n), in0=tmp, in1=tiles_of(k, "xb", n), op=ALU.add)
17	    after(i, dv, STEPS * u + 1).then_inc(dv, 1 if norm else STEPS - 1)
18	    if not norm:
19	        k.pool.wait_ge(dv, STEPS * (u + 1))
20	        k.pool.sem_inc(k.s["ow.pl"], 1)
21	def collect(k, n, u):
22	    k.pool.wait_ge(k.s["ow.dv"], STEPS * u + 2)
23	    first, tiles = UNITS[n]
24	    for i in range(first, first + tiles):
25	        exchange.collect(k, k.dram["y0"][i * 128 : i * 128 + 128, :], k["y0"][:, i, :], "x.y0", "ys")
~~~

beit/out.py 11-20 pads a total without mean: ow.pe by 3, ow.dv by 1 + 11 = 12, ow.pl by 1, so u 8 and 9 keep the counts. tiles_of, the o.pl increments, exchange, the pair ring and the FFN sizes stay unread and open. The question for this run: do the two overlaps that lost their order, the bias columns and b_wdn, end it as a race?

## Verdict

1. Change: beit_qkv now emits normalize(0) and normalize(1) before biases and the folds; load 24 of qwen.loads_ffn (first q_wdn block) waits for mm 18, and down.emit(4) becomes group 19.
2. Bias columns: PE puts biases in ps[3] F32 columns 512:515, and DVE reads them (ln_in.py 55-62). turn(1) writes BF16 columns 1024:2048 of ps[3], the same bytes (line 35). Before, normalize(1) stood on ACT behind the folds waiting for l.fold 2, so l.act 2 implied that DVE had read. Now normalize(1) waits for l.pl 6 alone; turn(1) waits for l.act 2 (line 32), and line 33 skips l.ev for tile 1. Nothing read orders the PE write after the DVE read.
3. b_wdn: q_wdn occupies WA to WB, over b_wdn (qwen plan 18, beit plan 18). mm rises once per group; mm 18 covers groups 0 to 17. beit/down.py 11 reads b_wdn in group 19. Before, mm 17 covered that reader, group 16. A second unordered overlap.
4. Closed: constants are 12704 + 3584 = 16288 of 17408 bytes; parts take 10 KiB of 10; the padded totals keep the ow counts (beit/out.py 11-20).
5. Open: FFN sizes, o.pl counts, exchange and pair-ring order, so a deadlock or refusal at build is not excluded. Hazard 2 weighs most: data race likely.

Forecast: data race.

## The check

~~~text
tile_stack_beit_qwen317_starcoder3.py: 44 modules, 1275 lines
E   concourse.bass_interp.WorkerRaceCondition: Worker process crashed during simulation: 1 (exit code 1), 2 (exit code 1), 3 (exit code 1), 4 (exit code 1), 5 (exit code 1), 6 (exit code 1), 7 (exit code 1), 8 (exit code 1)
E   Worker 1 raised bass_rust.PsumBankConflict: PSUM bank conflict (core 0): PE WRITE(pair3) and the earlier DVE READ(pair3) both use PSUM bank 7, partitions 0-31, and nothing orders them: the earlier instruction is DVE instruction #22 and engine PE is only synchronized with DVE instructions through #20. Two engines may not access one 2048-byte PSUM bank within the same 32-partition quadrant at the same time, reads included and whether or not their bytes overlap (here partitions 0-127 on DVE and 0-127 on PE): the bank is one single-ported RAM per partition and the hardware does not arbitrate. On trn2 the NEFF runs to completion and NRT reports TRAINIUM_NC_ERROR_TYPE_PSUM_COLLISION (NRT_EXEC_COMPLETED_WITH_ERR, code 1004), a colliding read can return corrupted data and a colliding Activation or DVE write is mostly dropped; measured for every pairing of a PE write, an Activation read or write and a DVE read or write in one block, clean across quadrants and across banks. Order the two with a semaphore wait, or put them on different banks. (neuron-cc's scheduler fences such pairs, in a p
E   Prior Instruction I-534 : DVE TensorCopy out=[dt.float32@timed_kernel/bcol_156_set:[[3, 128], [1, 3]]] in=[dt.float32@pair3_set+512:[[1024, 128], [1, 3]]]  update:S[l_fold]++1 layer=timed_kernel
E   Current Instruction I-555 :  PE Matmult wait:S[l_act]>=2 out=[dt.bfloat16@pair3_set+1024:[[2048, 128], [1, 128]]] in=[dt.bfloat16@timed_kernel/ident_94_set:[[128, 128], [1, 128]], dt.bfloat16@timed_kernel/xn_148_set+1024:[[2048, 128], [1, 128]]] start_tensor_calc=True stop_tensor_calc=True is_transpose=True tile_size=(128, 128) tile_position=(0, 0)  layer=timed_kernel
E   Prior READ AP: PhysicalAccessPattern(ap=[[1024, 128], [1, 3]], offset=512, dtype=dt.float32, dynamic_ap_info=None, memref='pair3', memsetref='pair3_set', shape_register=None, bass_ap=None)
E   Current WRITE AP: PhysicalAccessPattern(ap=[[2048, 128], [1, 128]], offset=1024, dtype=dt.bfloat16, dynamic_ap_info=None, memref='pair3', memsetref='pair3_set', shape_register=None, bass_ap=None)
E   Prior Instruction Traceback:
E     File "test_sim_stack_beit_qwen317_starcoder3.py", line 1161, in test_tile_stack_beit_qwen317_starcoder3
E       _rtest()
E     File "test_sim_stack_beit_qwen317_starcoder3.py", line 867, in test_tile_stack_beit_qwen317_starcoder3
E       _ret = tile_stack_beit_qwen317_starcoder3_kernel(tc, ins, outs)
E     File "src/main.py:12, in tile_stack_beit_qwen317_starcoder3_kernel
E       schedule__run(common_core__Core(tc, ins, outs))
E     File "src/schedule.py:15, in schedule__run
E       schedule__body(k)
E     File "src/schedule.py:36, in schedule__body
E       schedule__beit_qkv(k)
E     File "src/schedule.py:56, in schedule__beit_qkv
E       beit_ln_in__biases(k)
E     File "src/beit/ln_in.py:59, in beit_ln_in__biases
E       k.dve.tensor_copy(out=k["bcol"][:], in_=k.ps[3][:, 512:515]).then_inc(k.s["l.fold"], 1)
E   Current Instruction Traceback:
E     File "test_sim_stack_beit_qwen317_starcoder3.py", line 1161, in test_tile_stack_beit_qwen317_starcoder3
E       _rtest()
E     File "test_sim_stack_beit_qwen317_starcoder3.py", line 867, in test_tile_stack_beit_qwen317_starcoder3
E       _ret = tile_stack_beit_qwen317_starcoder3_kernel(tc, ins, outs)
E     File "src/main.py:12, in tile_stack_beit_qwen317_starcoder3_kernel
E       schedule__run(common_core__Core(tc, ins, outs))
E     File "src/schedule.py:15, in schedule__run
E       schedule__body(k)
E     File "src/schedule.py:36, in schedule__body
E       schedule__beit_qkv(k)
E     File "src/schedule.py:61, in schedule__beit_qkv
E       beit_ln_in__turn(k, 1)
E     File "src/beit/ln_in.py:37, in beit_ln_in__turn
E       t = k.pe.transpose(out[:, kt * 128 : kt * 128 + 128], k["xn"][:, i % 2, kt * 128 : kt * 128 + 128], k["ident"][:])
E   (The other workers' errors are in this exception's `raised`, and on stderr.)
1 failed
~~~

## Finding the cause

The run answered that the bias overlap fires as a PSUM conflict: PE write of turn(1), waiting for l_act 2, after the DVE bcol read in bank 7. The b_wdn overlap was not reached. This read of the changed src/schedule.py asks whether load 24 still carries mm 18.

~~~text
$ cat -n src/schedule.py | sed -n '29,84p'
29	def body(k):
30	    first = setup.first_loads(k)
31	    first = stream.issue(k, first, beit.loads(k)[4:] + qwen.loads(k), 4)
32	    setup.later_loads(k)
33	    first = stream.issue(k, first, qwen.loads_ffn(k, {0: [("a.op", 5)], 24: [("mm", 18)]}), 2)
34	    stream.issue(k, first, star.loads(k, {0: [("mm", 20)], 18: [("mm", 26)]}), 4)
35	    consts.emit(k)
36	    beit_qkv(k)
37	    mid.prepare(k)
38	    tables.emit(k)
39	    beit_attention(k)
40	    beit_ffn(k)
41	    qwen_attention(k)
42	    qwen_ffn(k)
43	    star_layer(k)
44	    collected(k, "y2c1", "x.y2c1", 3)
45	    for name, count in [("ys", 15), ("hs0", SENDS[0]), ("hs1", SENDS[1])] + [(f"ls{n}", 24 // 5 + (n < 24 % 5)) for n in range(5)]:
46	        k.pool.wait_ge(k.s[name], 16 * count)
47	SENDS = (5, 5)
48	def beit_qkv(k):
49	    k.pe.wait_ge(k.s["c.dve"], 1)
50	    consts.busy(k, 22, k.ps[2][:, 512:1024])
51	    vectors.columns(k)
52	    consts.means(k)
53	    for i in range(2):
54	        ln_in.stats(k, i)
55	        ln_in.normalize(k, i)
56	    ln_in.biases(k)
57	    for kt in range(8):
58	        ln_in.fold(k, kt)
59	    ln_in.turn(k, 0)
60	    ln_in.copy_out(k, 0)
61	    ln_in.turn(k, 1)
62	    ln_in.copy_out(k, 1)
63	    for i in range(2, 5):
64	        ln_in.stats(k, i)
65	        ln_in.normalize(k, i)
66	        qkv.matmul(k, i - 2)
67	        ln_in.turn(k, i)
68	        if i == 2:
69	            ln_in.copy_out(k, 2)
70	    ln_in.copy_out(k, 3)
71	    ln_in.copy_out(k, 4)
72	    qkv.matmul(k, 3)
73	    qkv.copy_out(k, 1)
74	    qkv.matmul(k, 4)
75	    qkv.copy_out(k, 0)
76	def beit_attention(k):
77	    for head in range(2):
78	        scores.matmul(k, 0, head)
79	        scores.soft(k, 0, head)
80	    for n in range(5):
81	        if n < 4:
82	            scores.matmul(k, n + 1, 0)
83	        if n:
84	            mix.flip(k, n - 1)
~~~

Line 33 carries mm 18 for load 24 and line 56 stands between the two normalize calls and turn(1); the lines do not reach down.emit(4). This read of the rest of the qwen part of src/schedule.py asks in which order on PE groups 17, 18 and 19 stand and what lies between them.

~~~text
$ cat -n src/schedule.py | sed -n '108,187p'
108	    up.emit(k, 0, 0, 0)
109	    mix.flip(k, 4)
110	    oproj.emit(k, 4)
111	    up.turn_hidden(k, 0, 0, 10)
112	    mid.total(k, 2, 2)
113	    down.emit(k, 0, 1, 10, 5)
114	    up.emit(k, 1, 2, 1)
115	    mid.mean(k, 2, 2)
116	    up.turn_hidden(k, 1, 2, 11)
117	    mid.gather(k, 2, 2, 1)
118	    down.emit(k, 1, 3, 11, 6)
119	    hand_over(k, 0, 3)
120	    q_in.mean(k, 0, 3)
121	    up.emit(k, 2, 4, 2)
122	    q_in.gather(k, 0, 3, 1)
123	    hand_over(k, 1, 4)
124	    up.emit(k, 3, 5, 3)
125	    q_in.mean(k, 1, 4)
126	    up.turn_hidden(k, 2, 4, 12)
127	def hand_over(k, j, u):
128	    out.total(k, j, u, True)
129	    out.collect(k, j, u)
130	    q_in.stats(k, j, u)
131	def qwen_attention(k):
132	    q_qkv.matmul(k, 0, 6, 4)
133	    q_in.gather(k, 1, 4, 2)
134	    q_qkv.rotate(k, 0, 6)
135	    down.emit(k, 2, 7, 12, 7)
136	    q_qkv.scale(k, 0)
137	    up.turn_hidden(k, 3, 5, 13)
138	    q_qkv.turn_rows(k, 0, 14)
139	    q_qkv.matmul(k, 1, 8, 5)
140	    q_scores.matmul(k, 0, 9, 14)
141	    q_qkv.rotate(k, 1, 8)
142	    q_scores.exp(k, 0, 9)
143	    mid.total(k, 3, 5)
144	    q_mix.divide(k, 0, 9)
145	    q_mix.emit(k, 0, 15, 10)
146	    q_qkv.scale(k, 1)
147	    q_oproj.emit(k, 0, 0, 10, 11, 8)
148	    mid.mean(k, 3, 5)
149	    q_oproj.emit(k, 0, 1, 10, 12, 9)
150	    q_qkv.turn_rows(k, 1, 16)
151	    q_scores.matmul(k, 1, 13, 16)
152	    q_scores.exp(k, 1, 13)
153	    mid.gather(k, 3, 5, 2)
154	    down.emit(k, 3, 14, 13, 10)
155	    q_mix.divide(k, 1, 13)
156	    q_mix.emit(k, 1, 17, 15)
157	    up.emit(k, 4, 16, 6)
158	    q_oproj.emit(k, 1, 0, 15, 17, 11)
159	    q_oproj.emit(k, 1, 1, 15, 18, 12)
160	    consts.table(k, ACTF.Silu)
161	    q_mid.total(k, 0, 6)
162	    q_mid.mean(k, 0, 6)
163	    up.turn_hidden(k, 4, 16, 18)
164	    q_mid.gather(k, 0, 6, 3)
165	    down.emit(k, 4, 19, 18, 13)
166	    gate_up.rows(k, 0)
167	    q_mid.total(k, 1, 7)
168	    q_mid.mean(k, 1, 7)
169	    q_mid.gather(k, 1, 7, 3)
170	def qwen_ffn(k):
171	    gate_up.emit(k, 0, 0, 20, 7)
172	    for n in (2, 3):
173	        out.total(k, n, n + 6, False)
174	        out.collect(k, n, n + 6)
175	    gate_up.emit(k, 0, 1, 21, 7)
176	    gate_up.rows(k, 1)
177	    gate_up.turn_hidden(k, 0, 0, 20, 19)
178	    gate_up.emit(k, 1, 0, 22, 8)
179	    gate_up.turn_hidden(k, 0, 1, 21, 20)
180	    q_down.emit(k, 0, 0, 23, 20, 14)
181	    q_down.emit(k, 0, 1, 24, 20, 15)
182	    gate_up.turn_hidden(k, 1, 0, 22, 21)
183	    gate_up.emit(k, 1, 1, 25, 8)
184	    q_out.total(k, 0, 10)
185	    q_out.collect(k, 0, 10)
186	    s_in.stats(k, 0, 10)
187	    gate_up.turn_hidden(k, 1, 1, 25, 22)
~~~

b_wdn ends the 24 KiB from WA and q_wdn begins at WA, so their overlap turns on KH, KT and HID, which no printed line gave; the widths 1024 and 2048 are written out in the two plan files. From the imports in both plan files: which values do the config files of the layers give them?

~~~text
$ grep -rnE '^(KH|KT|HID|HALF|D|T|TILES|CHUNKS|HEADS|EPS|SCALE|KH, |HEADS, |TILES, |D, |T, ).*=|^[A-Z][A-Z, ]*= ' src
src/main.py:3:EIGHT = ("core_a", "core_b", "hbm")
src/starcoder3/config.py:1:D, HID = 3072, 768
src/starcoder3/config.py:2:CHUNKS = 2
src/starcoder3/config.py:3:KT, KH = 24, 6
src/starcoder3/config.py:4:EPS = 1e-5
src/starcoder3/config.py:5:HALVES = (0, 1, 0)
src/starcoder3/config.py:6:HALF = 384
src/starcoder3/plan.py:4:FAR = ("x.s3g0", "x.s3g1", "x.s3s0", "x.s3s1", "x.y2c0", "x.y2c1")
src/qwen317/config.py:1:D, DH, HEADS, HID = 2048, 128, 2, 768
src/qwen317/config.py:2:CHUNKS = 2
src/qwen317/config.py:3:KT, KH = 16, 6
src/qwen317/config.py:4:EPS = 1e-6
src/qwen317/config.py:5:SCALE = 0.088388348
src/qwen317/config.py:6:HALF = 384
src/qwen317/plan.py:4:TABLES = [("cos", (128, CHUNKS, 64), BF), ("sin", (128, CHUNKS, 64), BF), ("rot1", (128, CHUNKS, 384), BF), ("rot2", (128, CHUNKS, 384), BF)]
src/qwen317/plan.py:5:OWNED = [("qx2", (128, CHUNKS, 256), F32), ("y1", (128, CHUNKS, 256), BF)]
src/qwen317/plan.py:6:ATTEND = [
src/qwen317/plan.py:11:FFN = [("qc0", (128, KT, 128), BF), ("qc1", (128, KT, 128), BF), ("qhid", (128, 2, HALF), BF), ("qhidT", (128, 2, KH, 128), BF)]
src/qwen317/plan.py:12:SEMS = ("n.cs", "n.rot", "n.act", "n.dv", "n.pl", "n.ex", "n.pn")
src/qwen317/plan.py:13:FAR = ("x.q0", "x.q1", "x.qs0", "x.qs1", "x.qf0", "x.qf1", "x.y1")
src/qwen317/qkv.py:6:DV = 7
src/schedule.py:47:SENDS = (5, 5)
src/common/parts.py:4:TABLE = [("part", (128, PARTS, 1024), BF)]
src/common/arena.py:3:KIB = 1024
src/common/arena.py:4:CONST = 16512
src/common/arena.py:5:WA = CONST + 17 * KIB
src/common/arena.py:6:WB = WA + 24 * KIB
src/common/arena.py:7:WC = WB + 24 * KIB
src/common/arena.py:8:WD = WC + 12 * KIB
src/common/arena.py:9:OWN = WD + 48 * KIB
src/common/arena.py:10:AGX = OWN + 15 * KIB
src/common/arena.py:11:RSX = AGX + 18 * KIB
src/common/arena.py:12:PART = RSX + 16 * KIB
src/common/arena.py:13:LIVE = PART + 10 * KIB
src/common/arena.py:14:END = CONST + 207 * KIB + 512
src/common/groups.py:2:USED = 7
src/common/core.py:3:ALU = mybir.AluOpType
src/common/core.py:4:ACTF = mybir.ActivationFunctionType
src/common/core.py:5:AX = mybir.AxisListType
src/common/core.py:6:CORES = 8
(85 lines in all)
~~~

Schedule lines 157-171 show that down.emit(4) is group 19 and follows q_oproj groups 17 and 18 and q_mid.total; KH 6 and the width 2048 of qwen plan 18 make q_wdn 24 KiB from WA, over b_wdn. Does a wait for l.fold 2 before turn(1), with load 24 guarded by mm 20, end the race and show whether another error follows?

The message names a PE write to pair3 in PSUM bank 7, the turn(1) transpose of ln_in.py waiting for l_act 2, not ordered with the DVE copy to bcol from columns 512:515 in biases. In the old order normalize(1) stood on ACT behind folds waiting for l.fold 2, so l.act 2 implied the DVE read. The hunk of beit_qkv in schedule.py puts normalize(1) before biases, and turn has no wait for l.fold. The patch restores that order with one PE wait. The second edit treats an overlap the run had not reached: schedule.py 33 lets q_wdn be loaded at mm 18, while down.emit(4), group 19 at line 165, still reads b_wdn in the same bytes; mm 20 covers it.

~~~diff
--- a/src/beit/ln_in.py
+++ b/src/beit/ln_in.py
@@ -30,6 +30,8 @@
     after(a, k.s["l.pl"], 3 * i + 3).then_inc(k.s["l.act"], 1)
 def turn(k, i):
     k.pe.wait_ge(k.s["l.act"], i + 1)
+    if i == 1:
+        k.pe.wait_ge(k.s["l.fold"], 2)
     if i >= 2:
         k.pe.wait_ge(k.s["l.ev"], i - 1)
     out = k.ps[3][:].bitcast(BF)[:, (i % 2) * 1024 : (i % 2) * 1024 + 1024]
--- a/src/schedule.py
+++ b/src/schedule.py
@@ -30,7 +30,7 @@
     first = setup.first_loads(k)
     first = stream.issue(k, first, beit.loads(k)[4:] + qwen.loads(k), 4)
     setup.later_loads(k)
-    first = stream.issue(k, first, qwen.loads_ffn(k, {0: [("a.op", 5)], 24: [("mm", 18)]}), 2)
+    first = stream.issue(k, first, qwen.loads_ffn(k, {0: [("a.op", 5)], 24: [("mm", 20)]}), 2)
     stream.issue(k, first, star.loads(k, {0: [("mm", 20)], 18: [("mm", 26)]}), 4)
     consts.emit(k)
     beit_qkv(k)
~~~

The bank 7 conflict between the bcol read and turn(1) should be gone, and no race on b_wdn should appear. The check likely passes; what stays unread, such as the o.pl counts of four units, could still stop it.

~~~text
tile_stack_beit_qwen317_starcoder3.py: 44 modules, 1277 lines
Relative error of output 0 in the simulator: 3.380e-03
Relative error of output 1 in the simulator: 4.868e-03
Relative error of output 2 in the simulator: 5.451e-03
1 passed
~~~

The fix was run again with one part left out at a time (lines of the changed kernel):
- src/beit/ln_in.py:33: needed; without it: E   concourse.bass_interp.WorkerRaceCondition: Worker process crashed during simulation: 1 (exit code 1), 2 (exit code 1), 3 (exit code 1), 4 (exit code 1), 5 (exit code 1), 6 (exit code 1), 7 (exit c
- src/schedule.py:33: needed; without it: E   concourse.bass_interp.WorkerRaceCondition: Worker process crashed during simulation: 1 (exit code 1), 3 (exit code 1), 4 (exit code 1), 6 (exit code 1), 7 (exit code 1), 8 (exit code 1)

## Why

In src/beit/ln_in.py, biases has DVE copy columns 512:515 of ps[3] into bcol, and turn(1) has PE write the same PSUM bank. The change to beit_qkv put stats(1) and normalize(1) ahead of biases and of the ACT folds that wait for l.fold 2, so turn(1)'s wait for l.act 2 no longer covered that read. The first run named this pair in bank 7. A second fault lay in src/schedule.py: the guard mm 18 let the q_wdn loads start before down.emit(4), group 19, had read b_wdn in the same bytes. Leaving out either part of the fix gave WorkerRaceCondition, but the printed line for the guard names no tile, so b_wdn rests on the source. With both, the check passed. Turn(1) held when ACT folds behind l.fold 2 preceded normalize(1), or PE itself waited for l.fold 2, and failed with neither.

Read before the verdict: src/beit/ln_in.py:1-70, src/common/arena.py:1-50, src/beit/plan.py:1-40, src/setup.py:1-45, src/qwen317/plan.py:1-50, src/common/stream.py:1-50, src/common/norms.py:1-68, src/beit/out.py:1-45.
